# Will this change to a Trainium2 kernel pass its check?

The kernel runs 3 model parts in a row (falcon, hunyuan, whisper) on the 8 cores of one Trainium2 chip. It is written with Tile and Bass and kept as a source tree under src/, which a build step joins into one file. The check builds it, runs it in the instruction-level simulator with the race detector on, and compares the outputs with a reference. The source before the change passes.

## The change

~~~diff
--- a/src/common/layout.py
+++ b/src/common/layout.py
@@ -12,13 +12,13 @@
     h2=64 * KB,
     x2=80 * KB,
     mix_src=88 * KB,
-    x=92 * KB, xn=100 * KB, h=108 * KB, w_qkv=124 * KB, v=148 * KB, ka=153 * KB, qa=161 * KB, pt=169 * KB,
-    mix=181 * KB, junk=182 * KB,
+    x=92 * KB, xn=100 * KB, h=108 * KB, w_qkv=124 * KB, v=148 * KB, ka=153 * KB, qa=157 * KB, alibi=161 * KB,
+    p=171 * KB, pt=179 * KB, mix=187 * KB,
     w_up2=92 * KB, w_up3=108 * KB, w_down1=124 * KB, w_down2=140 * KB, recv=156 * KB, part=168 * KB,
     rest=181 * KB,
 )
 FALCON_KEPT = [(189 * KB, SHARED[0])]
-FALCON_BANKS = dict(acc=(0, 1), s0=(2,), s1=(3,), st=(4,), pv=(6, 7))
+FALCON_BANKS = dict(acc=(0, 1), s0=(2, 4), s1=(3, 5), t=(6,), pv=(7,), d0=(2,), d1=(3,))
 R4 = 0
 R0 = R4 + 24640
 R5 = R0 + 32768
--- a/src/falcon/attention.py
+++ b/src/falcon/attention.py
@@ -1,102 +1,86 @@
-from src.common.base import ALU, BF, F32, MASKED, P, block
+from src.common.base import ALU, ACTF, BF, F32, MASKED, P, block
 from src.common.evacuate import ACT, DVE, copy, shift
 from src.common.exchange import Move
-from src.common.ordering import no_order
-from src.common.planner import Later, act_us, mm_us
-from src.common.softmax import divide_by_sums, exp_shifted, row_max
+from src.common.planner import Later, act_us, dve_us, mm_us
+from src.common.softmax import divide_by_sums
 from src.common.tensor import chain, turn
 from src.common.topology import NEAR_ENGINES, other_die, same_die
 from src.falcon.config import DH, HC, NB
+from src.falcon.constants import REACH
 def plan_attention(k, j, mix_src):
     nc, tag = k.nc, f"att{j}"
     q, keys = block(j), (j + 1) * P
     op = lambda name, ways, deps, prio, **kw: k.op(f"{tag}.{name}", ways, deps, 10 + j + prio, scope=tag, **kw)
-    m8 = k.next("m8", [P, HC], F32, 2)
-    m8a = k.next("m8a", [P, HC], F32, 2)
-    maxed = []
-    for pair in range(2):
-        for lo in range(0, keys, 512):
-            n = min(512, keys - lo)
-            s = [Later(lambda e=e: k.acc(f"s{e}")) for e in range(2)]
-            def pe(pair=pair, lo=lo, n=n, s=s):
-                for e in range(2):
-                    nc.tensor.matmul(
-                        s[e].open()[:, :n], lhsT=k.qa[:, pair, e, q], rhs=k.ka[:, pair, e, lo : lo + n],
-                        start=True, stop=True,
-                    )
-            deps = [k.q_done[j]] + [k.k_done[b] for b in range(lo // P, (lo + n) // P)] + k.ready_alibi
-            sc = op(f"s{pair}.{lo}", {"pe": (mm_us(n, 2), pe)}, deps, 0.5, opens=("s0", "s1"))
-            last = lo + n == keys
-            for e in range(2):
-                h = 2 * pair + e
-                def dve(h=h, e=e, lo=lo, n=n, s=s, last=last):
-                    if not last:
-                        row_max(nc, m8a[:, h : h + 1], s[e][:, :n])
-                        return
-                    junk, writer = k.junk.pop(0)
-                    one = nc.vector.tensor_tensor_reduce(
-                        junk[:, :n], s[e][:, :n], k.mask_q[:, 512 - n :], scale=1.0,
-                        scalar=(m8a[:, h : h + 1] if lo else MASKED), op0=ALU.add, op1=ALU.max,
-                        accum_out=m8[:, h : h + 1],
-                    )
-                    if writer is not None:
-                        no_order(k.tc, one, writer, "junk is never read")
-                    k.junk.append((junk, one.ins.name))
-                d = op(f"max{h}.{lo}", {"dve": (0.1 + n / 960.0, dve)}, [sc], 0.1, closes=[(sc, f"s{e}")])
-                if last:
-                    maxed.append(d)
-    mc = k.m_cols[j % 2]
+    cuts = [(max(0, keys - 512), keys)] + ([(0, keys - 512)] if keys > 512 else [])
+    low = [k.next(f"low{n}", [P, HC], F32, 2) for n in range(len(cuts))]
+    bias = [low[0]] + [k.next("bias", [P, HC], F32, 2) for _ in cuts[1:]]
     small = Later(lambda: k.acc("pv", (P, 512), F32, name="small"))
-    def cols():
-        nc.vector.tensor_scalar(
-            mc[:].rearrange("p a (b c) -> p a b c", b=2)[:, :, ::-1, 0], m8[:].rearrange("p (a b) -> p a b", a=2),
-            -1.0, None, ALU.mult,
-        )
     def small_bf(lo):
         return small.tile[:, lo : lo + P].bitcast(BF).rearrange("p (a b) -> p a b", a=2)
     def weighted():
         return small.tile[:, P : P + HC * (DH + 1)].rearrange("p (h e) -> p h e", h=HC)
-    def turn_max():
-        small.open()
-        for pair in range(2):
-            turn(nc, [(small_bf(0)[:, pair, :], mc[:, pair, :])], k.ident)
-    def put(engine):
-        for e, r in ((0, slice(64, 67)), (1, slice(0, 3))):
-            copy(nc, engine, k.qa[r, :, e, q], small_bf(0)[r])
-    a = op("cols", {"dve": (0.1, cols)}, maxed, 0.3)
-    b = op("turn_max", {"pe": (mm_us(P, 2), turn_max)}, [a], 0.1, opens="pv")
-    c = op("aux_q", {"dve": (0.55, lambda: put(DVE)), "act": (0.8, lambda: put(ACT))}, [b], 0.1)
-    pv_done = []
+    first, pv_done = None, []
     for pair in range(2):
-        pts = Later(lambda: k.next("pt", [P, 2, NB, P], BF, 3))
-        exps = []
-        for b0 in range(0, j + 1, 4):
-            nb = min(4, j + 1 - b0)
-            st = Later(lambda: k.acc("st", (P, 2, 4, P)))
-            def pe(pair=pair, b0=b0, nb=nb, st=st):
-                t = st.open()
+        heads, found, tiles = slice(2 * pair, 2 * pair + 2), [], []
+        for n, (lo, hi) in enumerate(cuts):
+            s, width = [Later(lambda e=e: k.acc(f"s{e}")) for e in range(2)], hi - lo
+            def pe(pair=pair, lo=lo, hi=hi, s=s):
                 for e in range(2):
-                    for i in range(nb):
-                        b = b0 + i
-                        nc.tensor.matmul(
-                            t[:, e, i, :], lhsT=k.ka[:, pair, e, block(b)], rhs=k.qa[:, pair, e, q],
-                            start=True, stop=(b < j),
-                        )
-                        if b == j:
-                            nc.tensor.matmul(t[:, e, i, :], lhsT=k.ident[:], rhs=k.mask_t[:], start=False, stop=True)
-            def act(b0=b0, nb=nb, st=st, pts=pts):
-                t = pts.tile if b0 else pts.open()
-                exp_shifted(nc, t[:, :, b0 : b0 + nb, :], st[:, :, :nb, :], 0.125)
-            cost = mm_us(P, 2 * nb + (2 if b0 + nb > j else 0))
-            sc = op(f"st{pair}.{b0}", {"pe": (cost, pe)}, [c], 0.2, opens="st")
-            exps.append(op(f"exp{pair}.{b0}", {"act": (act_us(2 * nb * P), act)}, [sc], 0.2, closes=[sc]))
+                    rows = slice(64 * e, 64 * e + 64)
+                    nc.tensor.matmul(
+                        s[e].open()[:, : hi - lo], lhsT=k.qa[rows, pair, q], rhs=k.ka[rows, pair, lo:hi],
+                        start=True, stop=True,
+                    )
+            ready = [k.q_done[j], *(k.k_done[b] for b in range(lo // P, hi // P)), *k.ready_alibi, k.scored]
+            sc = k.scored = op(f"s{pair}.{lo}", {"pe": (mm_us(width), pe)}, ready, 0.5, opens=("s0", "s1"))
+            tiles.append((sc, s))
+            end = REACH if n == 0 else 512
+            def least(e, n=n, pair=pair, s=s, table=slice(end - width, end)):
+                h, at = 2 * pair + e, s[e][:, : table.stop - table.start]
+                nc.vector.tensor_tensor_reduce(
+                    at, at, k.alibi[:, h, table], scale=1.0, scalar=-MASKED, op0=ALU.add, op1=ALU.min,
+                    accum_out=low[n][:, h : h + 1],
+                )
+            for e in range(2):
+                dve = lambda e=e, least=least: least(e)
+                found.append(op(f"low{2 * pair + e}.{lo}", {"dve": (0.1 + width / 960.0, dve)}, [sc], 0.1))
+        if len(cuts) > 1:
+            def both(heads=heads):
+                far = k.apart[:, j - 4, heads]
+                nc.vector.tensor_tensor(low[1][:, heads], low[1][:, heads], far, ALU.add)
+                nc.vector.tensor_tensor(low[0][:, heads], low[0][:, heads], low[1][:, heads], ALU.min)
+                nc.vector.tensor_tensor(bias[1][:, heads], low[0][:, heads], far, ALU.subtract)
+            found = [op(f"both{pair}", {"dve": (0.2, both)}, found, 0.1)]
+        for e in range(2):
+            h, p = 2 * pair + e, Later(lambda: k.next("p", [P, NB * P], BF, 4))
+            exps = []
+            for n, (lo, hi) in enumerate(cuts):
+                def act(n=n, lo=lo, hi=hi, e=e, h=h, p=p, s=tiles[n][1]):
+                    nc.scalar.activation(p.opened()[:, lo:hi], s[e][:, : hi - lo], ACTF.Exp, bias=bias[n][:, h : h + 1], scale=-1.0)
+                free = k.p_read[-4:-3]
+                ready = found if len(cuts) > 1 else [found[e]]
+                exps.append(op(f"exp{h}.{lo}", {"act": (act_us(hi - lo), act)}, [*ready, *free], 0.2, closes=[(tiles[n][0], f"s{e}")]))
             k.last_exp = exps[-1]
-        def weigh(pair=pair, pts=pts):
-            for h in (2 * pair, 2 * pair + 1):
-                e, o = h % 2, weighted()
-                chain(nc, o[:, h, :], [(pts[:, e, b, :], k.v[:, b, h, :]) for b in range(j + 1)])
-        us, values = mm_us(DH + 1, 2 * (j + 1)), [k.v_done[b] for b in range(j + 1)]
-        pv_done.append(op(f"pv{pair}", {"pe": (us, weigh)}, [*exps, *values], 0.0))
+            t = Later(lambda: k.acc("t", (P, NB, P), BF, name="turned"))
+            def turn_p(p=p, t=t):
+                return turn(nc, [(t.opened()[:, b, :], p[:, block(b)]) for b in range(j + 1)], k.ident)
+            a = op(f"turn{h}", {"pe": (mm_us(P, j + 1), turn_p)}, exps, 0.2, opens="t")
+            k.p_read.append(a)
+            pt = Later(lambda: k.next("pt", [P, NB, P], BF, 4))
+            out = lambda engine, pt=pt, t=t: copy(nc, engine, pt.open()[:, : j + 1, :], t[:, : j + 1, :])
+            ways = {
+                "dve": (0.08 + dve_us(keys, 2), lambda out=out: out(DVE)), "act": (act_us(keys), lambda out=out: out(ACT)),
+            }
+            b = op(f"turned{h}", ways, [a, *k.pt_read[-4:-3]], 0.1, closes=[a])
+            def weigh(h=h, pt=pt):
+                small.opened()
+                return chain(nc, weighted()[:, h, :], [(pt[:, n, :], k.v[:, n, h, :]) for n in range(j + 1)])
+            opens = None if first else "pv"
+            us, values = mm_us(DH + 1, j + 1), [k.v_done[n] for n in range(j + 1)]
+            c = op(f"pv{h}", {"pe": (us, weigh)}, [b, *values, first], 0.0, opens=opens)
+            first = first or c
+            k.pt_read.append(c)
+            pv_done.append(c)
     mix = k.next("mix", [P, HC, DH], BF, 2)
     def divide():
         divide_by_sums(nc, mix[:], weighted(), k.next("rec", [P, HC], F32, 2)[:])
@@ -108,7 +92,7 @@
             shift(nc, engine, mix_src[:, j % 2, f, :], small_bf(0)[:, f, :], k.vec("b_v", f))
     d = op("divide", {"dve": (0.75, divide)}, pv_done, 0.0)
     e = op("turn_mix", {"pe": (mm_us(P, 2), turn_mix)}, [d], 0.0)
-    return op("mix", {"act": (0.6, lambda: out(ACT)), "dve": (0.5, lambda: out(DVE))}, [e], 0.0, closes=[b])
+    return op("mix", {"act": (0.6, lambda: out(ACT)), "dve": (0.5, lambda: out(DVE))}, [e], 0.0, closes=[first])
 def plan_exchange_mix(k, s, mix_src, deps):
     def plan(rank):
         place = lambda to: k.mix_in[s][:, rank ^ to, :, :]
--- a/src/falcon/constants.py
+++ b/src/falcon/constants.py
@@ -1,11 +1,9 @@
 from concourse import bass
-import numpy as np
-from src.common.base import ACTF, ALU, BF, F32, P
-from src.common.constants import causal_mask
+from src.common.base import ALU, BF, F32, MASKED, P
 from src.common.evacuate import DVE, copy
 from src.common.planner import Later, mm_us
 from src.common.stream import Load
-from src.common.tensor import chain, warm
+from src.common.tensor import warm
 from src.common.vectors import Stack, on_all_partitions
 from src.falcon.config import HC, KD, T
 def plan_constants(k):
@@ -14,8 +12,8 @@
         k.consts.make_identity()
         k.consts.minus_half(nc.gpsimd)
     def warm_up(count):
-        junk = k.acc("st", (P, 2, 4, P), name="warm_up")
-        warm(nc, count, [junk[:, n % 2, n // 2, :] for n in range(8)], k.ident)
+        junk = k.acc("t", (P, 4, P), name="warm_up")
+        warm(nc, count, [junk[:, n, :] for n in range(4)], k.ident)
     k.keep_warm = lambda name, count, after, prio: op(
         name, {"pe": (mm_us(P, count), lambda: warm_up(count))}, [k.ready_ident, *after], prio
     )
@@ -58,64 +56,45 @@
     c = k.op("cols_" + names[0], {"dve": (0.2, lambda: copy(nc, DVE, out[:], turned[:]))}, [t], prio, closes=[t])
     for name in names:
         k.ready_vec[name] = c
-def plan_zero_scores(k):
-    nc, op = k.nc, k.op
-    k.ka = k.at("ka", [P, 2, 2, T], BF, "ka")
-    k.qa = k.at("qa", [P, 2, 2, T], BF, "qa")
-    def zero_ka(n):
-        return lambda: nc.gpsimd.memset(k.ka[:, n // 4, n // 2 % 2, n % 2 * T // 2 : (n % 2 + 1) * T // 2], 0.0)
-    def zero_qa(pair):
-        src = k.ident[:].unsqueeze(1).broadcast_to((P, 2 * T // P, P))
-        dst = k.qa[:, pair, :, :].rearrange("p e (a b) -> p (e a) b", b=P)
-        return lambda: nc.scalar.activation(dst, src, ACTF.Copy, scale=0.0)
-    piece = lambda n, deps: op(f"zero_ka{n}", {"pool": (0.46, zero_ka(n))}, [k.ready_ident, *deps], prio=0.7)
-    k.zeroed = [piece(n, []) for n in range(4)]
-    k.zeroed += [op(f"zero_qa{n}", {"act": (1.9, zero_qa(n))}, [k.ready_ident], prio=0.1) for n in range(2)]
-    k.zero_rest = lambda after: k.zeroed.extend(piece(n, [after]) for n in range(4, 8))
+def plan_scaled_vector(k, name, of, width, factor, prio):
+    out = k.keep(name, [P, width])
+    tile, at = k.vectors[of]
+    emit = lambda: k.nc.vector.tensor_scalar(out[:], tile[:, at : at + width], factor, None, ALU.mult)
+    k.vectors[name] = (out, 0)
+    k.ready_vec[name] = k.op(name, {"dve": (0.1, emit)}, [k.ready_vec[of]], prio)
+REACH = 640
+def plan_scores(k):
+    k.ka = k.at("ka", [P, 2, T], BF, "ka")
+    k.qa = k.at("qa", [P, 2, T], BF, "qa")
+    k.scored, k.p_read, k.pt_read = None, [], []
 def plan_alibi(k, after):
     nc, op = k.nc, k.op
-    k.mask_t = k.keep("mask_t", [P, P], BF)
-    k.mask_q = k.keep("mask_q", [P, 512], BF)
-    slope = k.keep("slope", [P, HC], BF)
-    k.m_cols = [k.keep(f"m_cols{n}", [P, 2, P], BF) for n in range(2)]
-    rows = np.zeros((3, T), np.float32)
-    rows[0] = 1.0
-    rows[1] = np.arange(T) // P * P
-    rows[2] = np.arange(T) % P
-    const = nc.inline_tensor(rows, name="alibi_rows")
-    def key_rows():
-        rows = ((0, slice(64, 67)), (1, slice(0, 3)))
-        parts = [(k.ka[r, pair, e, :], const[:, :]) for pair in range(2) for e, r in rows]
-        k.stream.plain(Load(k.ka, parts, nc.gpsimd))
-    def mask_t():
-        nc.gpsimd.memset(k.mask_t[:], 0.0)
-        causal_mask(nc, k.mask_t[:], keys_on_partitions=True)
-    def mask_q():
-        nc.gpsimd.memset(k.mask_q[:], 0.0)
-        causal_mask(nc, k.mask_q[:, 3 * P :])
-    def columns():
-        for mc in k.m_cols:
-            nc.vector.memset(mc[:], 0.0)
-            for at in (1, 2):
-                dst = mc[:].rearrange("p a (b c) -> p a b c", b=2)[:, :, ::-1, at]
-                nc.vector.tensor_scalar(dst, slope[:].rearrange("p (a b) -> p a b", a=2), 8.0, None, ALU.mult)
-    consts = Later(lambda: k.acc("acc", (P, 2), F32, name="aux_c"))
-    def turn():
-        t = consts.open()
-        for pair in range(2):
-            chain(nc, t[:, pair : pair + 1], [(k.m_cols[0][:, pair, :], k.ident[:, 0:1])])
-    col = k.keep("aux_c_sb", [P, 2])
-    def fill(pair, e):
-        r = (slice(64, 67), slice(0, 3))[e]
-        row = k.qa[r, pair, e, :]
-        return lambda: nc.vector.tensor_scalar(row, row, col[r, pair : pair + 1], None, ALU.add)
+    slope, ramp = k.keep("slope", [P, HC], BF), k.keep("ramp", [P, 4])
+    k.alibi = k.at("alibi", [P, HC, REACH], F32)
+    k.apart = k.keep("apart", [P, 4, HC])
+    minus = k.keep("minus_slope", [P, HC])
+    def count():
+        nc.gpsimd.iota(k.alibi[:, 0, :], pattern=[[1, REACH]], base=-512, channel_multiplier=0, allow_small_or_imprecise_dtypes=True)
+        nc.gpsimd.iota(ramp[:], pattern=[[P, 4]], base=0, channel_multiplier=0, allow_small_or_imprecise_dtypes=True)
+    def slopes():
+        nc.vector.tensor_scalar(minus[:], slope[:], -1.0, None, ALU.mult)
+    def scale(h):
+        return lambda: nc.gpsimd.tensor_scalar(k.alibi[:, h, :], k.alibi[:, 0, :], minus[:, h : h + 1], None, ALU.mult)
+    def mask():
+        own = k.alibi[:, :, 512:]
+        nc.gpsimd.affine_select(
+            out=own, in_=own, compare_op=ALU.is_ge, fill=-MASKED, base=0, pattern=[[0, HC], [-1, P]], channel_multiplier=1
+        )
+    def far():
+        for n in range(4):
+            nc.vector.tensor_scalar(k.apart[:, n, :], slope[:], ramp[:, n : n + 1], None, ALU.mult)
     load = lambda: k.stream.plain(on_all_partitions(k, slope, ["slope"], HC), queue=nc.gpsimd)
     sl = op("slope", {"pool": (1.0, load)}, [k.ready_ident], prio=0.6, lag=3.0)
-    kr = op("key_rows", {"pool": (2.4, key_rows)}, [*k.zeroed, after], prio=2, lag=3.0)
-    ma = [op(f.__name__, {"pool": (1.6, f)}, [after], prio=2) for f in (mask_t, mask_q)]
-    co = op("m_cols", {"dve": (0.85, columns)}, [sl, after], prio=3)
-    tu = op("turn_aux_c", {"pe": (0.2, turn)}, [co, k.ready_ident], prio=3, opens="acc")
-    cc = op("aux_c", {"dve": (0.1, lambda: copy(nc, DVE, col[:], consts[:]))}, [tu], prio=3, closes=[tu])
-    fi = [op(f"fill_qa{p}{e}", {"dve": (0.5, fill(p, e))}, [cc, *k.zeroed], prio=3) for p in range(2) for e in range(2)]
-    k.ready_alibi = [kr, *ma, *fi]
+    c = op("alibi_count", {"pool": (1.4, count)}, [k.ready_ident, after], prio=2)
+    m = op("minus_slope", {"dve": (0.1, slopes)}, [sl, after], prio=3)
+    last = c
+    for h in (3, 2, 1, 0):
+        last = op(f"alibi{h}", {"pool": (1.1, scale(h))}, [m, last], prio=2)
+    masked = op("alibi_mask", {"pool": (0.8, mask)}, [last], prio=2)
+    k.ready_alibi = [masked, op("apart", {"dve": (0.3, far)}, [sl, c], prio=3)]
 
--- a/src/falcon/down.py
+++ b/src/falcon/down.py
@@ -57,9 +57,9 @@
     rest = k.at("rest", [P, DC], F32, f"rest{s}", plus=s * 2 * KB)
     add = lambda: nc.vector.tensor_tensor(rest[:], k.x2[s][:], k.b_down[:], ALU.add)
     k.down_base[s] = got = k.ops(tag)(f"{tag}.base", {"dve": (0.6, add)}, [k.hid_ready[s][0]], 50 + s)
-    for i, bank in ((1, "acc"), (2, "s0"), (3, "acc")):
+    for i, bank in ((1, "acc"), (2, "d0"), (3, "acc")):
         k.added[s] = got = _plan_for_peer(k, s, i, bank, rest, [got])
-    return _plan_own(k, s, "s1", rest, [got])
+    return _plan_own(k, s, "d1", rest, [got])
 def make_outbuf(k):
     k.outbuf = [Rows(k.at("outbuf", [P, 8, DC], BF, f"outbuf{s}", plus=8 * s * KB)) for s in range(NS)]
     k.own = [k.at("own", [P, DC], BF, f"own{s}", plus=s * KB) for s in range(NS - 1)] + [k.outbuf[NS - 1][:, 0, :]]
--- a/src/falcon/ln1.py
+++ b/src/falcon/ln1.py
@@ -5,7 +5,7 @@
 from src.common.planner import Later, act_us, mm_us
 from src.common.stream import Load
 from src.falcon.config import D, EPS, KD
-from src.falcon.constants import plan_alibi, plan_vectors
+from src.falcon.constants import plan_alibi, plan_scaled_vector, plan_vectors
 from src.falcon.qkv import plan_kq, plan_loads_qkv, plan_v
 def plan_rstd(k, name, stats, after, prio):
     nc = k.nc
@@ -106,12 +106,12 @@
         return k.turned
     at = normalize(0, (("s0", "dve"), ("s1", "act")))
     k.keep_warm("warm_k", 8, [k.turned], 19.9)
-    k.zero_rest(k.x_done[0])
     plan_vectors(k, ("b_k", "b_q", "b_v"), 0.5, 0.9, k.ready_ident, at[KD - 1])
+    plan_scaled_vector(k, "nb_q", "b_q", 2, -0.125, 0.9)
     turned = normalize_share("q", 4, k.h_mid, 0.6, at[0], 11.0)
     plan_alibi(k, after=turned)
     project(0, at, after=k.keep_warm("warm_q", 16, [turned], 0.6))
-    at = normalize(1, (("pv", "dve"), ("pv", "act")), after=turned)
+    at = normalize(1, (("t", "dve"), ("pv", "act")), after=turned)
     project(1, at)
     normalize_share("h", 8, k.h_in, 2.5, at[0], 15.0)
     for n in (1, 2, 3):
--- a/src/falcon/plan.py
+++ b/src/falcon/plan.py
@@ -5,7 +5,7 @@
 from src.common.topology import arms
 from src.falcon.attention import plan_attention, plan_exchange_mix
 from src.falcon.config import DC, KD, NB, NS
-from src.falcon.constants import plan_constants, plan_zero_scores
+from src.falcon.constants import plan_constants, plan_scores
 from src.falcon.down import make_outbuf, plan_down, plan_gather, plan_load_w_down, plan_store, store_ops
 from src.falcon.ln1 import plan_ln1_qkv
 from src.falcon.oproj import plan_ln2, plan_loads_o, plan_o_proj
@@ -21,10 +21,9 @@
     k.stats2 = [RowStats(k.st2[s][:], k.keep(f"ln2_sums{s}", [P, 3])) for s in range(NS)]
     k.exchange.open(Block([k.h_mid, k.h_in, *k.mix_in, *k.h2, *k.st2], 21))
     plan_constants(k)
-    plan_zero_scores(k)
+    plan_scores(k)
     plan_ln1_qkv(k)
     plan_loads_o(k)
-    k.junk = [(k.at("junk", [P, 512], BF, f"junk{n}", plus=n * KB), None) for n in range(2)]
     mix_src = [k.at("mix_src", [P, 2, 2, P], BF, f"mix_src{s}", plus=s * KB) for s in range(NS)]
     mixed = [plan_attention(k, j, mix_src[j // 2]) for j in range(NB)]
     sent = [plan_exchange_mix(k, s, mix_src[s], mixed[2 * s : 2 * s + 2]) for s in range(NS)]
--- a/src/falcon/qkv.py
+++ b/src/falcon/qkv.py
@@ -1,5 +1,5 @@
 from src.common.base import BF, P, block
-from src.common.evacuate import ACT, DVE, copy, shift
+from src.common.evacuate import ACT, DVE, copy, scale_shift
 from src.common.layout import KB
 from src.common.planner import Later, act_us, dve_us, mm_us
 from src.common.weights import Weight, rows_along
@@ -19,7 +19,7 @@
     k.op("v_ones", {"dve": (0.1, lambda: nc.vector.memset(k.v[:, :, :, DH], 1.0))}, prio=0)
 def plan_kq(k, n, name, rhs, cols, deps, prio, after=None):
     nc = k.nc
-    bias, dst = {"w_k": ("b_k", k.ka), "w_q": ("b_q", k.qa)}[name]
+    bias, dst, factor = {"w_k": ("b_k", k.ka, 1.0), "w_q": ("nb_q", k.qa, -0.125)}[name]
     size = cols.stop - cols.start
     acc = Later(lambda: k.acc("acc", (P, 2, 256), name="kq"))
     step = 4 if size > P else 8
@@ -32,18 +32,17 @@
     parts = [part(f, lo) for f in range(2) for lo in range(0, KD, step)]
     first, last = k.plan.accumulate("acc", parts, prio, after, f"qkv{n}")
     k.last_pe = last
-    halves = [(e, slice(64 * e, 64 * e + 64)) for e in range(2)]
     def out(name, fs, deps, closes=()):
         def run(engine):
-            outs = [(dst[r, f, e, cols], acc[r, f, :size], k.vec(bias, f)[r]) for f in fs for e, r in halves]
-            return [shift(nc, engine, *one) for one in outs][-1]
+            outs = [(dst[:, f, cols], acc[:, f, :size], factor, k.vec(bias, f)) for f in fs]
+            return [scale_shift(nc, engine, *one) for one in outs][-1]
         ways = {
-            "act": (2 * len(fs) * act_us(size, True), lambda: run(ACT)),
-            "dve": (2 * len(fs) * (0.15 + dve_us(size)), lambda: run(DVE)),
+            "act": (len(fs) * act_us(size, True), lambda: run(ACT)),
+            "dve": (len(fs) * (0.15 + dve_us(size)), lambda: run(DVE)),
         }
         if n < 2:
             del ways["dve"]
-        return k.op(name, ways, [*deps, k.ready_vec[bias], *k.zeroed], 9, closes=closes, scope=f"qkv{n}")
+        return k.op(name, ways, [*deps, k.ready_vec[bias]], 9, closes=closes, scope=f"qkv{n}")
     if n < 2:
         half = out(f"{name[2]}{n}.out0", (0,), [last])
         return out(f"{name[2]}{n}.out1", (1,), [last, half], [first])
--- a/src/hunyuan/ahead.py
+++ b/src/hunyuan/ahead.py
@@ -154,7 +154,7 @@
     ready = op("alloc", {"dve": (1.4, alloc)}, [f.down_pe[3, 3]], 4, scope="h_alloc")
     out = {}
     for tt in range(NT):
-        tag, where = f"qkv{tt}", ("s0", "s1")[tt % 2]
+        tag, where = f"qkv{tt}", ("d0", "d1")[tt % 2]
         at = lambda what, engine, us, emit, deps, prio, tag=tag, **kw: op(
             f"h_{tag}.{what}", {engine: (us, emit)}, deps, prio, scope="h_" + tag, **kw)
         qk, vv = Later(lambda: f.acc("acc", (128, 2, SL), name="qk")), Later(lambda w=where: f.acc(w, (128, SL), name="vv"))
~~~

## Review

The change adds p and alibi, moves pt, deals out the PSUM banks anew and drops the zeroing of ka and qa. Which lines of src/ define acc, opened, at, next and keep, and which use FALCON_BANKS?

~~~text
$ grep -rnE 'FALCON_BANKS|FALCON_KEPT|def (acc|opened|open|at|next|keep|op|ops|scale_shift|shift|copy|turn|chain|warm|block|divide_by_sums|dve_us|act_us|mm_us)\b|class Later|MASKED =|ready_alibi|zeroed' src
src/hunyuan/attention.py:57:    def shift(n, maxima):
src/common/evacuate.py:3:def copy(nc, engine, out, in_):
src/common/evacuate.py:5:def shift(nc, engine, out, in_, bias):
src/common/evacuate.py:9:def scale_shift(nc, engine, out, in_, scale, bias):
src/common/base.py:8:MASKED = -(2.0**100)
src/common/base.py:12:def block(i, n=1):
src/common/arena.py:33:    def next(self):
src/common/arena.py:41:    def next(self):
src/common/arena.py:50:    def at(self, key, shape, dtype, name=None, plus=0):
src/common/arena.py:52:    def keep(self, name, shape, dtype, frame=None):
src/common/tensor.py:1:def chain(nc, out, pairs, first=True, last=True):
src/common/tensor.py:9:def turn(nc, moves, ident):
src/common/tensor.py:14:def warm(nc, n, outs, operand):
src/common/vectors.py:17:    def turn(self, k, ps):
src/common/layout.py:20:FALCON_KEPT = [(189 * KB, SHARED[0])]
src/common/layout.py:21:FALCON_BANKS = dict(acc=(0, 1), s0=(2,), s1=(3,), st=(4,), pv=(6, 7))
src/common/layout.py:79:    for kept in (FALCON_KEPT, HUNYUAN_KEPT + EARLY, WHISPER_KEPT + WHISPER_EARLY):
src/common/layout.py:84:    _apart("hunyuan's first weights beside falcon's down phase", down + FALCON_KEPT + first + _of(HUNYUAN, part66=288))
src/common/layout.py:87:    _apart("hunyuan's modulation beside falcon's up phase", up + FALCON_KEPT + mods)
src/common/exchange.py:32:    def open(self, block):
src/common/context.py:30:    def keep(self, name, shape, dtype=F32, frame=None):
src/common/context.py:34:    def warm(self, n, bank, operand):
src/common/context.py:36:    def next(self, key, shape, dtype, n):
src/common/softmax.py:10:def divide_by_sums(nc, out, pv, rec):
src/common/planner.py:2:def mm_us(n, count=1):
src/common/planner.py:4:def act_us(n, scaled=False):
src/common/planner.py:6:def dve_us(n, rate=1):
src/common/planner.py:17:class Later:
src/common/planner.py:20:    def open(self):
src/common/planner.py:23:    def opened(self):
src/common/planner.py:36:    def op(self, name, ways, deps=(), prio=0, opens=None, closes=(), lag=SEM_US, pace=None, scope=None):
src/falcon/constants.py:72:    k.zeroed = [piece(n, []) for n in range(4)]
src/falcon/constants.py:73:    k.zeroed += [op(f"zero_qa{n}", {"act": (1.9, zero_qa(n))}, [k.ready_ident], prio=0.1) for n in range(2)]
src/falcon/constants.py:74:    k.zero_rest = lambda after: k.zeroed.extend(piece(n, [after]) for n in range(4, 8))
src/falcon/constants.py:103:    def turn():
src/falcon/constants.py:114:    kr = op("key_rows", {"pool": (2.4, key_rows)}, [*k.zeroed, after], prio=2, lag=3.0)
src/falcon/constants.py:119:    fi = [op(f"fill_qa{p}{e}", {"dve": (0.5, fill(p, e))}, [cc, *k.zeroed], prio=3) for p in range(2) for e in range(2)]
src/falcon/constants.py:120:    k.ready_alibi = [kr, *ma, *fi]
src/falcon/attention.py:27:            deps = [k.q_done[j]] + [k.k_done[b] for b in range(lo // P, (lo + n) // P)] + k.ready_alibi
src/falcon/context.py:5:from src.common.layout import FALCON, FALCON_BANKS, FALCON_KEPT
(45 lines in all)
~~~

The grep placed Later and op in src/common/planner.py, the kept span and the banks in src/common/layout.py lines 20 and 21, and layout checks at lines 79, 84 and 87. How do open, opened, opens and closes choose the order of emission, and does anything in the planner limit a bank that has two slots?

~~~text
$ cat -n src/common/planner.py | sed -n '1,80p'
1	from src.common.ordering import under, wait_for
2	def mm_us(n, count=1):
3	    return count * max(n / 1950.0 + 0.0005, 0.026)
4	def act_us(n, scaled=False):
5	    return (0.27 if scaled else 0.18) + n / 1200.0
6	def dve_us(n, rate=1):
7	    return 0.07 + n / (960.0 * rate)
8	SEM_US = 0.12
9	class Op:
10	    __slots__ = ("name", "ways", "deps", "prio", "opens", "closes", "lag", "end", "seq", "engine", "last", "pace")
11	    def __init__(self, name, ways, deps, prio, opens, closes, lag, seq, pace):
12	        self.name, self.ways, self.prio, self.lag = name, ways, prio, lag
13	        self.opens = (opens,) if isinstance(opens, str) else opens or ()
14	        self.closes = [c if isinstance(c, tuple) else (c, c.opens[0]) for c in closes]
15	        self.deps = [d for d in (*deps, pace) if d is not None]
16	        self.seq, self.end, self.engine, self.last, self.pace = seq, None, None, None, pace
17	class Later:
18	    def __init__(self, make):
19	        self.make, self.tile = make, None
20	    def open(self):
21	        self.tile = self.make()
22	        return self.tile
23	    def opened(self):
24	        return self.open() if self.tile is None else self.tile
25	    def __getitem__(self, key):
26	        return self.tile[key]
27	class Planner:
28	    def __init__(self, tc, exchange, banks):
29	        self.tc, self.nc, self.exchange, self.ops = tc, tc.nc, exchange, []
30	        self.clock = {"sp": 0.9}
31	        self.slots, self.turn, self.log = {}, {}, []
32	        for tag, n in banks.items():
33	            self.add_banks(tag, n)
34	    def add_banks(self, tag, n):
35	        self.slots[tag], self.turn[tag] = [0.0] * n, 0
36	    def op(self, name, ways, deps=(), prio=0, opens=None, closes=(), lag=SEM_US, pace=None, scope=None):
37	        if scope:
38	            ways = {engine: (us, under(self.nc, scope, emit)) for engine, (us, emit) in ways.items()}
39	        one = Op(name, ways, deps, prio, opens, list(closes), lag, len(self.ops), pace)
40	        self.ops.append(one)
41	        return one
42	    def accumulate(self, tag, steps, prio, after=None, scope=None):
43	        first = prev = None
44	        for name, us, emit, deps in steps:
45	            opens = tag if first is None else None
46	            prev = self.op(name, {"pe": (us, emit)}, [prev or after, *deps], prio, opens=opens, scope=scope)
47	            first = first or prev
48	        return first, prev
49	    def load(self, name, mbytes, emit, deps=(), prio=0, pace=None):
50	        return self.op(name, {"sp": (mbytes / 0.29, emit)}, deps, prio, lag=2.3, pace=pace)
51	    def send(self, name, emit, deps, prio, lag):
52	        return self.op(name, {"pool": (0.5, emit)}, deps, prio, lag=lag, scope=name)
53	    def settle(self, name, group, sent, us, prio):
54	        a = self.op(name + ".wait", {name: (us, lambda: None)}, [sent], lag=0.0)
55	        return self.op(name, {"pool": (0.1, lambda: self.exchange.settle(group))}, [a], prio, scope=name)
56	    def _start(self, o, eng):
57	        ready = 0.0
58	        for d in o.deps:
59	            ready = max(ready, d.end + (d.lag if d.engine != eng else 0.0))
60	        for tag in o.opens:
61	            slot = self.slots[tag][self.turn[tag]]
62	            if slot is None:
63	                return None
64	            ready = max(ready, slot)
65	        return max(ready, self.clock.get(eng, 0.0))
66	    def _pick(self, avail):
67	        first, able = {}, {}
68	        for o in avail:
69	            found = [(s + cost, s, eng) for eng, (cost, _) in o.ways.items() if (s := self._start(o, eng)) is not None]
70	            if found:
71	                _, start, eng = min(found)
72	                able.setdefault(eng, []).append((start, o))
73	                first[eng] = min(first.get(eng, start), start)
74	        assert able, "planner: every available op waits for a PSUM bank, such as " + avail[0].name
75	        eng = min(first, key=first.get)
76	        start, o = min(
77	            ((start, o) for start, o in able[eng] if start <= first[eng] + 0.02), key=lambda so: (so[1].prio, so[1].seq)
78	        )
79	        return o, eng, start
80	    def run(self):
~~~

Which byte ranges do the FALCON regions and the kept tiles take?

~~~text
$ cat -n src/common/layout.py | sed -n '1,80p'
1	KB = 1024
2	END = 207 * KB + 512
3	SHARED = (209920, END)
4	FALCON = dict(
5	    w_up0=0, w_up1=16 * KB,
6	    x_late=0,
7	    h_in=16 * KB,
8	    w_o=32 * KB,
9	    mix_in=48 * KB,
10	    outbuf=32 * KB,
11	    own=76 * KB,
12	    h2=64 * KB,
13	    x2=80 * KB,
14	    mix_src=88 * KB,
15	    x=92 * KB, xn=100 * KB, h=108 * KB, w_qkv=124 * KB, v=148 * KB, ka=153 * KB, qa=161 * KB, pt=169 * KB,
16	    mix=181 * KB, junk=182 * KB,
17	    w_up2=92 * KB, w_up3=108 * KB, w_down1=124 * KB, w_down2=140 * KB, recv=156 * KB, part=168 * KB,
18	    rest=181 * KB,
19	)
20	FALCON_KEPT = [(189 * KB, SHARED[0])]
21	FALCON_BANKS = dict(acc=(0, 1), s0=(2,), s1=(3,), st=(4,), pv=(6, 7))
22	R4 = 0
23	R0 = R4 + 24640
24	R5 = R0 + 32768
25	E1 = R5 + 13824
26	R2 = E1 + 21440
27	R1 = R2 + 34144
28	R3 = R1 + 30976
29	E2 = R3 + 16896
30	E3 = E2 + 23904
31	HUNYUAN = dict(
32	    wmodA=156 * KB, wmodB=167 * KB, cond=180 * KB, silt=180 * KB + 352, sil=180 * KB + 384, part66=180 * KB + 416,
33	    bm01r=R2 + 11264, wqkv=R2 + 16896, bqkvr=R2 + 28512, hrows=R2 + 29920,
34	    bqkv=R2 - 1056, sq=R2 - 1568, ss=R2 - 1184, hT=R2, zn=R2 + 30048, z=R3 + 5632,
35	    w_o=R1, w_cq=R0, w_co=R2, qT=R4, kT=R4 + 3072, V=R4 + 6144, pt=R4 + 8288, mix=R4 + 22112,
36	    memx=R3, wckv=R5 + 8192,
37	    p=R4, cpt=R4 + 4096, mix2=R4 + 7168, mix2T=R4 + 9984, q2=R4 + 12096, x2b=R4 + 13632, csq=R4 + 15744,
38	    qc=R5, cT=R5 + 3072, x2rows=R5 + 5184, rall=R5 + 8000, x2tok=R5 + 11072, cAll=R3,
39	    w_up=R1, part=R1 + 16896, w_down=R0, gate=R0 + 16896, hid=R0 + 22528,
40	    t4=R4, o=R4 + 5632, xb=R4 + 7168, u3=R4 + 17856, recv0=R1 + 25344, outg0=R1 + 28160, recv=R2, outg=R2 + 16896,
41	)
42	EARLY = [(E1, R2 - 1568), (E2, E3)]
43	HUNYUAN_KEPT = [(E3, SHARED[0])]
44	HUNYUAN_BANKS = dict(
45	    condT=(5,), modps=(6, 7), b01ps=(5,), bqkvps=(6,), turnh=(4,),
46	    tp=(4, 5, 6, 7),
47	    e=(0, 2),
48	    xot=(1, 2), mxt=(3,), acc=(0, 1, 2),
49	    cacc=(0, 1), cs=(3, 4, 7, 3, 0, 1, 4, 7), css=(2,), ctp=(5,), cpv=(6,), m2t=(2,), coacc=(0, 1, 7),
50	    mean=(3,), var=(4,), gps=(6, 7, 6), bps=(5,), xps=(6, 7),
51	    up=(0, 1, 2, 3, 4, 5), dn=(6, 7, 6, 0, 1, 2) + (0, 1) * 6,
52	)
53	WHISPER = dict(
54	    mem0=R1 + 16896, mem1=R1 + 19456, mem2=R1 + 22016,
55	    memT=R1, w_up=R0, w_down=R2, w_coO=R0 + 22528, w_coC=R0 + 25088,
56	)
57	WHISPER_EARLY = [(E1, R2), (E2, E3), (R4 + 9280, R4 + 17856)]
58	WHISPER_BESIDE = [(R3, E2), (R1 + 7680, R1 + 16896), (R5, R5 + 11072), (R4 + 17856, R0), (R0 + 31744, R5),
59	                  (R0 + 16896, R0 + 22528), (R2 + 16896, R2 + 19712)]
60	WHISPER_BEHIND = [(R1 + 16896, R1 + 25344), (R0 + 26368, R0 + 31744), (R0 + 12800, R0 + 16896), (R4, R4 + 9280),
61	                  (R2 + 12800, R2 + 16896), (R2 + 19712, R1)]
62	WHISPER_KEPT = WHISPER_BESIDE + WHISPER_BEHIND
63	WHISPER_BANKS = dict(
64	    lnA=(5,), hT=(7, 5), b_qkv=(2,), xres=(3,), qk=(6,), v=(7,),
65	    qkT=(5,), qkcT=(7,), s=(6, 5, 7), sPT=(6,), smix=(5,),
66	    ahead=(2, 0, 1), memT=(0, 1), kv=(2, 3, 4), kv_late=(6, 7),
67	    x=(5, 6), gram=(7,),
68	    cqrows=(0,), cqgb=(5,), cq=(7,), cqT=(7,), cqcT=(5,),
69	    cs=(0, 3), PT=(0, 3, 1, 4), norm=(0,), co=(2,), coc=(5,),
70	    upgb=(4,), x2t=(7,), up=(0, 1, 2, 3, 4), dn=(7, 5, 0), ln3=(6,), red=(4,),
71	)
72	def _apart(what, spans):
73	    spans = sorted(spans)
74	    for (_, end), (start, _) in zip(spans, spans[1:]):
75	        assert end <= start, (what, end, start)
76	def _of(places, **sizes):
77	    return [(places[key], places[key] + size) for key, size in sizes.items()]
78	def check():
79	    for kept in (FALCON_KEPT, HUNYUAN_KEPT + EARLY, WHISPER_KEPT + WHISPER_EARLY):
80	        _apart("spans of a layer", kept + [SHARED])
~~~

The planner lines show that an op with opens does not start before the slot at its turn is free, and layout.py gives mix_src 88 KB and kept tiles from 189 KB. The change adds p and alibi, moves pt and mix and deals out banks 4 to 7 anew, and the score table may be misaligned with apart. Which lines use bank tags, slopes, sizes or these regions?

~~~text
$ grep -rnE '"(s0|s1|st|pv|d0|d1|t|s)"|"slope|slope"|^(T|NB|HC|DH|DC|NS|S|HD|D|KD)\b.*=|ready_vec\[|add_banks|HUNYUAN_BANKS|\.at\("(rest|part|recv|h_in|x2|pt|mix|w_down|w_up|v|xn|x)"|qa\b|ka\b|junk|mask_[tq]|last_exp' src/falcon
src/falcon/down.py:41:    part = k.at("part", [P, DC], BF, f"part{s}_{i}", plus=(3 * s + i - 1) * DC * 2)
src/falcon/down.py:57:    rest = k.at("rest", [P, DC], F32, f"rest{s}", plus=s * 2 * KB)
src/falcon/down.py:60:    for i, bank in ((1, "acc"), (2, "s0"), (3, "acc")):
src/falcon/down.py:62:    return _plan_own(k, s, "s1", rest, [got])
src/falcon/config.py:2:T, D, FF = 1024, 2048, 8192
src/falcon/config.py:4:NB = T // P
src/falcon/config.py:5:KD = D // P
src/falcon/config.py:6:NS = 4
src/falcon/config.py:7:HC = 4
src/falcon/config.py:9:DC = D // 4
src/falcon/config.py:16:        "b_q": (EVERY,), "b_k": (EVERY,), "b_v": (EVERY,), "slope": (EVERY,),
src/falcon/constants.py:17:        junk = k.acc("st", (P, 2, 4, P), name="warm_up")
src/falcon/constants.py:18:        warm(nc, count, [junk[:, n % 2, n // 2, :] for n in range(8)], k.ident)
src/falcon/constants.py:45:        k.ready_vec[name] = ready
src/falcon/constants.py:55:    turned = Later(lambda: k.acc("s1", (P, rows.height), BF, name="cols_t"))
src/falcon/constants.py:57:    t = k.op("turn_" + names[0], {"pe": (0.2, turn)}, [*loads, k.ready_ident, turn_after], prio, opens="s1")
src/falcon/constants.py:60:        k.ready_vec[name] = c
src/falcon/constants.py:63:    k.ka = k.at("ka", [P, 2, 2, T], BF, "ka")
src/falcon/constants.py:64:    k.qa = k.at("qa", [P, 2, 2, T], BF, "qa")
src/falcon/constants.py:65:    def zero_ka(n):
src/falcon/constants.py:66:        return lambda: nc.gpsimd.memset(k.ka[:, n // 4, n // 2 % 2, n % 2 * T // 2 : (n % 2 + 1) * T // 2], 0.0)
src/falcon/constants.py:67:    def zero_qa(pair):
src/falcon/constants.py:69:        dst = k.qa[:, pair, :, :].rearrange("p e (a b) -> p (e a) b", b=P)
src/falcon/constants.py:71:    piece = lambda n, deps: op(f"zero_ka{n}", {"pool": (0.46, zero_ka(n))}, [k.ready_ident, *deps], prio=0.7)
src/falcon/constants.py:73:    k.zeroed += [op(f"zero_qa{n}", {"act": (1.9, zero_qa(n))}, [k.ready_ident], prio=0.1) for n in range(2)]
src/falcon/constants.py:77:    k.mask_t = k.keep("mask_t", [P, P], BF)
src/falcon/constants.py:78:    k.mask_q = k.keep("mask_q", [P, 512], BF)
src/falcon/constants.py:79:    slope = k.keep("slope", [P, HC], BF)
src/falcon/constants.py:88:        parts = [(k.ka[r, pair, e, :], const[:, :]) for pair in range(2) for e, r in rows]
src/falcon/constants.py:89:        k.stream.plain(Load(k.ka, parts, nc.gpsimd))
src/falcon/constants.py:90:    def mask_t():
src/falcon/constants.py:91:        nc.gpsimd.memset(k.mask_t[:], 0.0)
src/falcon/constants.py:92:        causal_mask(nc, k.mask_t[:], keys_on_partitions=True)
src/falcon/constants.py:93:    def mask_q():
src/falcon/constants.py:94:        nc.gpsimd.memset(k.mask_q[:], 0.0)
src/falcon/constants.py:95:        causal_mask(nc, k.mask_q[:, 3 * P :])
src/falcon/constants.py:110:        row = k.qa[r, pair, e, :]
src/falcon/constants.py:112:    load = lambda: k.stream.plain(on_all_partitions(k, slope, ["slope"], HC), queue=nc.gpsimd)
src/falcon/constants.py:113:    sl = op("slope", {"pool": (1.0, load)}, [k.ready_ident], prio=0.6, lag=3.0)
src/falcon/constants.py:115:    ma = [op(f.__name__, {"pool": (1.6, f)}, [after], prio=2) for f in (mask_t, mask_q)]
(75 lines in all)
~~~

The planner lines show that a slot is taken in turn, but placement and release of tiles lie elsewhere; grep named src/common/arena.py for next, at and keep. Where is a tile placed over older bytes, or on a bank with two tags such as s0 and d0 on bank 2?

~~~text
$ cat -n src/common/arena.py | sed -n '1,80p'
1	from src.common.base import bytes_of
2	from src.common.layout import END
3	BANK = 2048
4	class Arena:
5	    def __init__(self, tc, stack):
6	        self.sbuf = stack.enter_context(tc.sbuf_pool(name="arena", bufs=1))
7	        self.psum = stack.enter_context(tc.psum_pool(name="banks", bufs=1))
8	        self.serial = 0
9	    def _name(self, name):
10	        self.serial += 1
11	        return f"{name}_{self.serial}"
12	    def tile(self, name, shape, dtype, offset):
13	        assert offset + bytes_of(shape, dtype) <= END, (name, shape, offset)
14	        return self.sbuf.tile(list(shape), dtype, name=self._name(name), offset=offset)
15	    def bank(self, name, shape, dtype, bank):
16	        return self.psum.tile(list(shape), dtype, name=self._name(name), offset=BANK * bank)
17	class Frame:
18	    def __init__(self, arena, spans):
19	        self.arena, self.spans = arena, [list(span) for span in spans]
20	    def take(self, size):
21	        for span in self.spans:
22	            if span[0] + size <= span[1]:
23	                span[0] += size
24	                return span[0] - size
25	        raise MemoryError(f"{size} bytes, left: {self.spans}")
26	    def tile(self, name, shape, dtype):
27	        return self.arena.tile(name, shape, dtype, self.take(bytes_of(shape, dtype)))
28	class Ring:
29	    def __init__(self, arena, name, shape, dtype, offset=0, n=1, banks=None):
30	        self.arena, self.name, self.shape, self.dtype = arena, name, shape, dtype
31	        self.offset, self.banks, self.turn = offset, banks, 0
32	        self.n = n if banks is None else len(banks)
33	    def next(self):
34	        k, self.turn = self.turn % self.n, self.turn + 1
35	        if self.banks is not None:
36	            return self.arena.bank(self.name, self.shape, self.dtype, self.banks[k])
37	        return self.arena.tile(self.name, self.shape, self.dtype, self.offset + k * bytes_of(self.shape, self.dtype))
38	class Turns:
39	    def __init__(self, tiles):
40	        self.tiles, self.turn = tiles, 0
41	    def next(self):
42	        self.turn += 1
43	        return self.tiles[(self.turn - 1) % len(self.tiles)]
44	class Memory:
45	    def __init__(self, arena, places, kept, banks, **frames):
46	        self.arena, self.places, self.banks = arena, places, banks
47	        self.kept = Frame(arena, kept)
48	        self.frames = {name: Frame(arena, spans) for name, spans in frames.items()}
49	        self.taken = dict.fromkeys(banks, 0)
50	    def at(self, key, shape, dtype, name=None, plus=0):
51	        return self.arena.tile(name or key, shape, dtype, self.places[key] + plus)
52	    def keep(self, name, shape, dtype, frame=None):
53	        return self.frame(frame).tile(name, shape, dtype)
54	    def frame(self, name):
55	        return self.kept if name is None else self.frames[name]
56	    def ring(self, key, shape, dtype, n=1, frame=None):
57	        if key in self.banks:
58	            return Ring(self.arena, key, shape, dtype, banks=self.banks[key])
59	        if key in self.places:
60	            return Ring(self.arena, key, shape, dtype, self.places[key], n)
61	        return Ring(self.arena, key, shape, dtype, self.frame(frame).take(n * bytes_of(shape, dtype)), n)
62	    def bank(self, key, shape, dtype, at=None, name=None):
63	        if at is None:
64	            banks = self.banks[key]
65	            at = banks[self.taken[key] % len(banks)]
66	            self.taken[key] += 1
67	        return self.arena.bank(name or key, shape, dtype, at)
~~~

The planner lines shown end at run, line 80, so the assignment of slots on closing was not shown. In which order does run emit ops, and when is a PSUM slot marked free again, given that s0 and s1 now have two slots each?

~~~text
$ cat -n src/common/planner.py | sed -n '80,130p'
80	    def run(self):
81	        waits, users, avail, held = {}, {}, [], {}
82	        for o in self.ops:
83	            pending = [d for d in o.deps if d.end is None]
84	            for d in pending:
85	                users.setdefault(d, []).append(o)
86	            if pending:
87	                waits[o] = len(pending)
88	            else:
89	                avail.append(o)
90	        self.ops = []
91	        while avail:
92	            o, eng, start = self._pick(avail)
93	            avail.remove(o)
94	            for tag in o.opens:
95	                turn = self.turn[tag]
96	                held[o, tag], self.slots[tag][turn] = turn, None
97	                self.turn[tag] = (turn + 1) % len(self.slots[tag])
98	            cost, emit = o.ways[eng]
99	            o.engine, o.end = eng, start + cost
100	            self.clock[eng] = o.end
101	            self.log.append((start, o.end, eng, o.name))
102	            o.last = emit()
103	            if o.pace:
104	                wait_for(self.tc, o.last, o.pace.last, "pacing")
105	            for opener, tag in o.closes:
106	                assert (opener, tag) in held, f"planner: {o.name} closes {opener.name}, which holds no bank"
107	                self.slots[tag][held.pop((opener, tag))] = o.end + SEM_US
108	            for u in users.get(o, ()):
109	                waits[u] -= 1
110	                if not waits[u]:
111	                    del waits[u]
112	                    avail.append(u)
113	        assert not waits, "planner: unreachable ops, such as " + next(iter(waits)).name
114	def in_order(words, jobs):
115	    for word in words.split():
116	        jobs[word[0]](*map(int, word[1:]))
117	class Background:
118	    def __init__(self, stream, units, clash, mark):
119	        self.stream, self.units, self.clash, self.mark = stream, units, clash, mark
120	        self.evacuate, self.pending = None, ""
121	        self.loads = []
122	    def run(self, names, load=True):
123	        for name in names.split():
124	            assert not self.clash(self.pending, name), (self.pending, name)
125	            with self.stream.nc.named_scope("bg_" + name):
126	                after = self.units.pop(name)()
127	            self.settle()
128	            self.evacuate, self.pending = after, name
129	            if self.loads and load:
130	                self.stream.behind([self.loads.pop(0)], self.mark())
~~~

Those lines answer: arena.py places tiles at fixed offsets, Planner.run emits by availability and frees a slot on closing. Open hazards: warm_up on t without opens, p and pt reuse order, qa/ka and alibi bytes, d0 and d1 beside s0 and s1, alibi against apart. How does normalize in ln1.py hold t against warm_q, and what closes it?

~~~text
$ cat -n src/falcon/ln1.py | sed -n '46,125p'
46	        )
47	        k.turned = t
48	        half, prev = per // 2, None
49	        us = {"act": act_us(P, True), "dve": 0.27}[engine]
50	        for first in (lo, lo + half):
51	            prev = op(
52	                f"evac{tag}.{first}",
53	                {engine: (half * us, lambda out_of=out_of, first=first: out_of(first))},
54	                [t, k.ready_vec[gains[0]], prev], prio, closes=[t] if first > lo else (),
55	            )
56	            for d in range(first, first + half):
57	                out[d] = prev
58	    return out
59	def plan_ln1_qkv(k):
60	    nc = k.nc
61	    k.k_done, k.q_done, k.v_done, k.x_done = {}, {}, {}, {}
62	    x, loaded = {}, {}
63	    def load_local(b, parts, prio):
64	        x[b] = k.at("x", [P, D], BF, f"x{b}", plus=b * 4 * KB)
65	        ops = []
66	        for i in range(parts):
67	            def emit(c=slice(i * D // parts, (i + 1) * D // parts)):
68	                load = Load(x[b][:], [(x[b][:, c], k.ins["x"][block(b), c])])
69	                return k.stream.plain(load) if parts > 1 else k.stream.section(f"x{b}", [[load]])
70	            ops.append(k.load(f"x{b}.{i}", 0.5 / parts, emit, prio=prio))
71	        loaded[b] = [ops[i * parts // 4] for i in range(4)]
72	    def load_shared(tag, plus, first, per, queue):
73	        x[tag] = k.at("x_late", [P, D], BF, f"x{tag}", plus=plus)
74	        def emit():
75	            row = (k.core.on(queue) // per + first) * P
76	            k.stream.section(f"x{tag}", [[Load(x[tag][:], [(x[tag][:], k.ins["x"][bass.ds(row, P), :])], queue)]])
77	        return emit
78	    load_local(0, 2, 0.1)
79	    plan_loads_qkv(k)
80	    emit = load_shared("q", 0, 2, 4, nc.scalar)
81	    loaded["q"] = [k.op("xq", {"act": (0.5, emit)}, [k.ready_pid_act], -0.5, lag=4.5)] * 4
82	    load_local(1, 1, 0.2)
83	    loaded["h"] = [k.load("xh", 0.5, load_shared("h", 4 * KB, 4, 2, nc.sync), prio=0.5)] * 4
84	    h0 = k.at("h", [P, 2, KD, P], BF, "h0")
85	    share, k.x_read = {}, []
86	    def normalize(b, ways, after=None):
87	        xn, normed = plan_ln1_block(k, b, x[b], loaded[b], b, after=after)
88	        k.x_done[b] = normed
89	        return plan_turn(k, b, xn, normed, lambda d: h0[:, b, d, :], ("g_a", "b_a"), b + 0.5, ways)
90	    def project(b, at, after=None):
91	        cols, src = block(b), lambda d: h0[:, b, d, :]
92	        k.k_done[b] = plan_kq(k, b, "w_k", src, cols, at, 20 + b)
93	        k.q_done[b] = plan_kq(k, b, "w_q", src, cols, at, 20 + b, after)
94	        if b == 0:
95	            after = k.keep_warm("warm_v", 16, [k.last_pe], 20.4)
96	        k.v_done[b] = plan_v(k, b, src, at, 20.5 + b, after, bank=f"s{b}")
97	    def normalize_share(tag, n, into, prio, after, lag):
98	        xn, normed = plan_ln1_block(k, tag, x[tag], loaded[tag], prio, chunks=n, after=after)
99	        own = k.at("x_late", [P, n, P], BF, "own_" + tag, plus={"q": 8, "h": 10}[tag] * KB)
100	        gains = ("g_a" + tag, "b_a" + tag)
101	        at = plan_turn(k, tag, xn, normed, lambda d: own[:, d, :], gains, prio, (("s0", "act"),))
102	        def send():
103	            k.exchange.broadcast(into[:], own[:].rearrange("p d t -> p (d t)"), tag, repeat="R p f -> S p R f")
104	        share[tag] = k.send(f"send_{tag}", send, list(set(at.values())), prio, lag)
105	        k.x_read.append(k.settle(f"settle_{tag}", tag, share[tag], 22.0, 8.5))
106	        return k.turned
107	    at = normalize(0, (("s0", "dve"), ("s1", "act")))
108	    k.keep_warm("warm_k", 8, [k.turned], 19.9)
109	    k.zero_rest(k.x_done[0])
110	    plan_vectors(k, ("b_k", "b_q", "b_v"), 0.5, 0.9, k.ready_ident, at[KD - 1])
111	    turned = normalize_share("q", 4, k.h_mid, 0.6, at[0], 11.0)
112	    plan_alibi(k, after=turned)
113	    project(0, at, after=k.keep_warm("warm_q", 16, [turned], 0.6))
114	    at = normalize(1, (("pv", "dve"), ("pv", "act")), after=turned)
115	    project(1, at)
116	    normalize_share("h", 8, k.h_in, 2.5, at[0], 15.0)
117	    for n in (1, 2, 3):
118	        sent = share["q" if n == 1 else "h"]
119	        at = {d: sent for d in range(KD)}
120	        if n == 1:
121	            src = k.h_mid[:].rearrange("p (b h) (d t) -> p b h d t", b=2, t=P)
122	        else:
123	            src = k.h_in[:, 4 * n - 8 : 4 * n - 4, :].rearrange("p (b h) (d t) -> p b h d t", b=2, t=P)
124	        per = 4 if n == 1 else 8
125	        rhs = lambda d, src=src, per=per: src[:, :, d // per, d % per, :]
~~~

Line 54 closes the turn's bank with the second half's evacuation; in config.py T is 1024 and NB is T // P. By the diff the slopes enter through alibi and apart, and warm_up allocates t without a slot. Which lines anywhere in src/ call keep_warm or use banks t, s0, s1, st, pv, d0 or d1?

~~~text
$ grep -rnE 'keep_warm|acc\(.?f?"(s0|s1|st|pv|d0|d1|t)"|opens=.*"(s0|s1|st|pv)"|"st"|"s0"|"s1"|"pv"|k\.acc =|def acc|banks=|BANKS' src
src/hunyuan/attention.py:63:        st, tag = Later(lambda: k.bank("e", [128, 2, 512], F32, name="st")), f"h_exp{n}{pair}"
src/hunyuan/attention.py:67:        pv, tag, last = Later(lambda: k.bank("tp", [128, 3, E + 1], F32, name="pv")), f"h_pv{n}", None
src/hunyuan/ahead.py:157:        tag, where = f"qkv{tt}", ("s0", "s1")[tt % 2]
src/hunyuan/context.py:3:from src.common.layout import EARLY, HUNYUAN, HUNYUAN_BANKS, HUNYUAN_KEPT
src/hunyuan/context.py:7:        memory = Memory(program.arena, HUNYUAN, HUNYUAN_KEPT, HUNYUAN_BANKS, early=EARLY)
src/whisper/plan.py:5:from src.whisper.context import core_registers, keep_warm
src/whisper/plan.py:50:    run, warm = k.bg.run, lambda n, bank=4: keep_warm(k, n, bank)
src/whisper/plan.py:98:    bg, run, warm = k.bg, k.bg.run, lambda n, bank: keep_warm(k, n, bank)
src/whisper/plan.py:153:    keep_warm(k, 6, 6)
src/whisper/plan.py:155:    co_projection(k, lambda: keep_warm(k, 2, 3))
src/whisper/plan.py:159:    keep_warm(k, 4, 6)
src/whisper/plan.py:163:    keep_warm(k, 6, 5)
src/whisper/context.py:4:from src.common.layout import WHISPER, WHISPER_BANKS, WHISPER_EARLY, WHISPER_KEPT
src/whisper/context.py:10:        memory = Memory(program.arena, WHISPER, WHISPER_KEPT, WHISPER_BANKS, early=WHISPER_EARLY)
src/whisper/context.py:19:def keep_warm(k, n, bank):
src/common/arena.py:29:    def __init__(self, arena, name, shape, dtype, offset=0, n=1, banks=None):
src/common/arena.py:58:            return Ring(self.arena, key, shape, dtype, banks=self.banks[key])
src/common/tensor.py:5:def accumulate(nc, slots):
src/common/layout.py:21:FALCON_BANKS = dict(acc=(0, 1), s0=(2,), s1=(3,), st=(4,), pv=(6, 7))
src/common/layout.py:44:HUNYUAN_BANKS = dict(
src/common/layout.py:63:WHISPER_BANKS = dict(
src/common/planner.py:42:    def accumulate(self, tag, steps, prio, after=None, scope=None):
src/falcon/down.py:60:    for i, bank in ((1, "acc"), (2, "s0"), (3, "acc")):
src/falcon/down.py:62:    return _plan_own(k, s, "s1", rest, [got])
src/falcon/constants.py:17:        junk = k.acc("st", (P, 2, 4, P), name="warm_up")
src/falcon/constants.py:19:    k.keep_warm = lambda name, count, after, prio: op(
src/falcon/constants.py:55:    turned = Later(lambda: k.acc("s1", (P, rows.height), BF, name="cols_t"))
src/falcon/constants.py:57:    t = k.op("turn_" + names[0], {"pe": (0.2, turn)}, [*loads, k.ready_ident, turn_after], prio, opens="s1")
src/falcon/attention.py:28:            sc = op(f"s{pair}.{lo}", {"pe": (mm_us(n, 2), pe)}, deps, 0.5, opens=("s0", "s1"))
src/falcon/attention.py:49:    small = Later(lambda: k.acc("pv", (P, 512), F32, name="small"))
src/falcon/attention.py:67:    b = op("turn_max", {"pe": (mm_us(P, 2), turn_max)}, [a], 0.1, opens="pv")
src/falcon/attention.py:75:            st = Later(lambda: k.acc("st", (P, 2, 4, P)))
src/falcon/attention.py:91:            sc = op(f"st{pair}.{b0}", {"pe": (cost, pe)}, [c], 0.2, opens="st")
src/falcon/context.py:5:from src.common.layout import FALCON, FALCON_BANKS, FALCON_KEPT
src/falcon/context.py:9:        super().__init__(program, "falcon", 0, Memory(program.arena, FALCON, FALCON_KEPT, FALCON_BANKS))
src/falcon/context.py:10:        self.plan = Planner(self.tc, self.exchange, {tag: len(banks) for tag, banks in FALCON_BANKS.items()})
src/falcon/context.py:12:    def acc(self, tag, shape=(P, 512), dtype=F32, name=None):
src/falcon/ln1.py:95:            after = k.keep_warm("warm_v", 16, [k.last_pe], 20.4)
src/falcon/ln1.py:101:        at = plan_turn(k, tag, xn, normed, lambda d: own[:, d, :], gains, prio, (("s0", "act"),))
src/falcon/ln1.py:107:    at = normalize(0, (("s0", "dve"), ("s1", "act")))
(46 lines in all)
~~~

The ln1.py lines show the calls for warm_q and warm_v; by the diff keep_warm gives its op no opens, while normalize(1) moves its first turn onto t. By the diff, cut 1 ends at table column 512 while apart holds 128 times j-4 slopes, a likely mismatch for j of 4 to 6. Do printed lines in reference.py show what slope multiplies, and its size?

~~~text
$ grep -rnE 'slope|alibi|softmax|tril|2\.0 ?\*\*|rtol|atol|math\.sqrt|DH|head' reference.py
3:2. One HunyuanDiT-style layer on 768 patches: shift, scale and gate from a condition vector, per-head norms, attention over 256 text tokens.
36:        "falcon_slope": (2.0 ** (-8.0 * jnp.arange(1, 33, dtype=jnp.float32) / 32)).astype(jnp.bfloat16),
104:def _falcon(x, g_a, b_a, w_q, b_q, w_k, b_k, w_v, b_v, w_o, b_o, g_m, b_m, w_up, b_up, w_down, b_down, slope):
105:    x, g_a, b_a, w_q, b_q, w_k, b_k, w_v, b_v, w_o, b_o, g_m, b_m, w_up, b_up, w_down, b_down, slope = (a.astype(jnp.float32) for a in (x, g_a, b_a, w_q, b_q, w_k, b_k, w_v, b_v, w_o, b_o, g_m, b_m, w_up, b_up, w_down, b_down, slope))
112:    s = s - slope.reshape(32, 1, 1, 1) * jnp.abs(gap).astype(jnp.float32)
114:    mix = jnp.einsum("kgtr,rke->tkge", jax.nn.softmax(s, axis=-1), val).reshape(1024, 2048)
135:    mix = jnp.einsum("kgtr,rke->tkge", jax.nn.softmax(s, axis=-1), val).reshape(768, 1408)
144:    mix = jnp.einsum("kgtr,rke->tkge", jax.nn.softmax(s, axis=-1), val).reshape(768, 1408)
164:    mix = jnp.einsum("kgtr,rke->tkge", jax.nn.softmax(s, axis=-1), val).reshape(96, 1280)
172:    mix = jnp.einsum("kgtr,rke->tkge", jax.nn.softmax(s, axis=-1), val).reshape(96, 1280)
183:def reference(falcon_x, falcon_g_a, falcon_b_a, falcon_w_q, falcon_b_q, falcon_w_k, falcon_b_k, falcon_w_v, falcon_b_v, falcon_w_o, falcon_b_o, falcon_g_m, falcon_b_m, falcon_w_up, falcon_b_up, falcon_w_down, falcon_b_down, falcon_slope, hunyuan_mem, hunyuan_cond, hunyuan_w_mod, hunyuan_b_mod, hunyuan_w_q, hunyuan_
184:    y0 = _falcon(falcon_x, falcon_g_a, falcon_b_a, falcon_w_q, falcon_b_q, falcon_w_k, falcon_b_k, falcon_w_v, falcon_b_v, falcon_w_o, falcon_b_o, falcon_g_m, falcon_b_m, falcon_w_up, falcon_b_up, falcon_w_down, falcon_b_down, falcon_slope)
~~~

The earlier grep showed hunyuan ahead.py at line 157 taking s0 and s1 in falcon's banks, and HUNYUAN_BANKS puts condT and b01ps on bank 5, now also falcon's s1. Which work does ahead.py start beside falcon, on which banks, and after which falcon op?

~~~text
$ cat -n src/hunyuan/ahead.py | sed -n '20,99p'
20	def receive(k):
21	    k.mods = k.keep("mods", [128, 8, 6 * KT])
22	    k.modT = k.keep("modT", [128, 4 * KT])
23	    return [k.mods]
24	def plan_mods(k, f, free):
25	    op, load = f.plan.op, f.plan.load
26	    k.start()
27	    k.part = k.at("part66", [128, 6 * KT], F32)
28	    a = load("h_cond", 0.1, lambda: load_cond(k), free, prio=1.6)
29	    a = op("h_silu", {"pe": (0.3, lambda: cond_columns(k))}, [a], 39, scope="h_silu")
30	    a = op("h_silu.tanh", {"act": (0.4, lambda: silu_tanh(k))}, [a, f.hid_ready[0][0]], 8, scope="h_silu")
31	    silu = op("h_silu.mult", {"dve": (0.7, lambda: silu_multiply(k))}, [a], 8, scope="h_silu")
32	    done, beside = [], [f.up_read[s][q] for s in range(4) for q in range(4)][1:15]
33	    for n in range(3):
34	        cell, tag = {}, f"h_mods{n}"
35	        cols = [slice(t, D, KT) for t in range(KT)] if n == 0 else [block(j) for j in range(KT)]
36	        def loads(n=n, cell=cell):
37	            cell["w"], plan = plan_wmod(k, ("wmodA", "wmodB")[n % 2], 2 * n * D, 2 * D, pieces=2)
38	            return [k.stream.plain(one) for one in plan][0]
39	        def multiply(half, i, cols=cols, cell=cell):
40	            if half + i == 0:
41	                cell["ps"] = k.bank("modps", [128, 2 * KT, 2], F32)
42	            mod_multiply(k, cell["ps"], cell["w"], cols, half, i)
43	        def total(n=n, cell=cell):
44	            k.nc.vector.tensor_reduce(k.part[:, 22 * n:22 * n + 22], cell["ps"][:], AXX, ALU.add)
45	        pace = f.up_read[1][n - 1] if n else None
46	        one = load(tag + ".load", 1.0, loads, [*free, *done[:n - 1]], prio=1.65, pace=pace)
47	        for j, (half, i) in enumerate(((0, 0), (0, 1), (1, 0), (1, 1))):
48	            pe, behind = (lambda half=half, i=i, multiply=multiply: multiply(half, i)), beside[5 * n + j]
49	            one = op(f"{tag}.{j}", {"pe": (0.3 if n else 0.65, pe)}, [one, silu, behind], 39, scope="h_mods")
50	        done.append(one)
51	        op(tag + ".sum", {"dve": (0.3, total)}, [one], 8, scope="h_mods")
52	def plan_ahead(k, f, loaded, gather_last, store_last):
53	    op, send = f.plan.op, f.plan.send
54	    f.plan.add_banks("tp", len(k.memory.banks["tp"]))
55	    alloc_stats(k)
56	    def run(name, steps, deps, prio):
57	        for n, (engine, us, emit) in enumerate(steps):
58	            deps = [op(f"{name}.{n}", {engine: (us, emit)}, deps, prio, scope="h_" + name)]
59	        return deps[0]
60	    def at_once(name, steps, deps, prio):
61	        emit = lambda: [emit() for _, _, emit in steps]
62	        first = op(name, {steps[0][0]: (steps[0][1], emit)}, deps, prio, scope="h_" + name)
63	        return op(name + ".rest", {name: (sum(us + SEM_US for _, us, _ in steps[1:]), lambda: None)}, [first])
64	    k.mod01 = k.keep("mod01", [128, 22])
65	    gather = lambda: k.exchange.broadcast(k.mods[:], k.part[:], "all", repeat="R p t -> S p R t")
66	    sent = send("send_mods", gather, [], 6, 8.0)
67	    table = lambda: k.nc.scalar.preload_act_table_set("natural_log_exp_and_others")
68	    op("h_table", {"act": (1.3, table)}, [f.hid_ready[3][3]], 8, scope="h_table")
69	    vectors = at_once("vectors", early_vector_steps(k), [loaded], 50.4)
70	    heads = at_once("heads", head_vector_steps(k), [vectors], 50.4)
71	    bias = at_once("bias", bias_steps(k), [heads], 50.4)
72	    finish = lambda: mod_finish(k, k.mods[:, :, 0:2 * KT], k.mod01[:], k.b01[:])
73	    mod = run("mod", [("dve", 0.7, finish)], [sent, vectors], 50.5)
74	    applied = []
75	    for tt in range(NT):
76	        stats = run(f"stats{tt}", stats_steps(k, tt), [f.here[tt // 2]], 51.0 + tt // 2)
77	        apply = lambda tt=tt: ln_apply(k, tt)
78	        applied.append(run(f"apply{tt}", [("dve", 0.6, apply)], [stats, *f.stored[tt // 2]], 51.1 + tt // 2))
79	    turned = {}
80	    for t0 in range(0, NT, 2):
81	        steps, deps, tag = turn_steps(k, t0, t0 + 1), [mod, *applied[t0:t0 + 2]], f"turn{t0}"
82	        turned[t0 // 2] = []
83	        for n in range(0, len(steps), 2):
84	            (pe, us, emit), (engine, us_out, out) = steps[n:n + 2]
85	            first = op(f"{tag}.{n}", {pe: (us, emit)}, deps, 52.5 + 0.1 * t0, opens="tp", scope="h_" + tag)
86	            done = op(f"{tag}.{n}.out", {engine: (us_out, out)}, [first], 4, closes=[first], scope="h_" + tag)
87	            turned[t0 // 2].append(done)
88	    heads_out = plan_qkv(k, f, op, turned, bias)
89	    settled = f.settle("settle_parts", "all", f.copied[3, 3], 9.0, 8.5)
90	    loads = plan_loads(k, f, turned[NT // 2 - 1], settled)
91	    gained = plan_text_kv(k, op, loads["text"], settled)
92	    opened = op("h_open", {"pool": (0.9, lambda: open_first(k, f.outbuf[3]))}, [f.finished, f.here[2], sent, settled], 4, scope="h_open")
93	    shared = send("h_share", lambda: text_share(k), [opened, gained], 4, 8.0)
94	    gathered = send("gather3", gather_last, [shared], 6, 8.0)
95	    def store():
96	        hold(k.nc.sync, k.Vall[:])
97	        store_last()
98	    op("h_store3", {"sp": (3.5, store)}, [gathered, loads["w_cq"]], 70)
99	    plan_late(k, op, loads["text"], sent)
~~~

The printed ln1.py lines begin inside plan_turn's body, after the lines that open the bank, so they did not show how it takes its bank. In plan_turn, does the op open the bank at its turn and close it only after the last evacuation, so that warm_up could land in between?

~~~text
$ cat -n src/falcon/ln1.py | sed -n '10,47p'
10	def plan_rstd(k, name, stats, after, prio):
11	    nc = k.nc
12	    a = k.op(name + "_ve", {"dve": (0.1, lambda: stats.add_eps(nc, EPS))}, [after], prio)
13	    power = lambda: stats.rstd_by_pool(nc, k.consts.minus_half(nc.gpsimd))
14	    return k.op(name, {"pool": (0.6, power)}, [a, k.ready_ident], prio)
15	def plan_ln1_block(k, tag, x, loaded, prio, chunks=KD, after=None):
16	    nc, op = k.nc, k.ops(f"ln1_{tag}")
17	    stats = RowStats.on(k.next("ln1_st", [P, 27], F32, 2), 4)
18	    key, plus = {0: ("xn", 0), 1: ("xn", 4 * KB), "q": ("x_late", 12 * KB), "h": ("x_late", 14 * KB)}[tag]
19	    xn = k.at(key, [P, P, chunks], BF, f"xn_{tag}", plus=plus)
20	    def add(i):
21	        return lambda: stats.add(nc, i, x[:, i * 512 : (i + 1) * 512])
22	    done = [op(f"stats{tag}.{i}", {"dve": (0.6, add(i))}, [loaded[i], after], prio) for i in range(4)]
23	    ag = op(f"aggr{tag}", {"dve": (0.27, lambda: stats.combine(nc))}, done, prio)
24	    ready = plan_rstd(k, f"rs{tag}", stats, ag, prio)
25	    def norm():
26	        src = x[:].rearrange("p (a b) -> p a b", b=KD)
27	        if chunks < KD:
28	            src = src[:, :, bass.ds((k.core.on(nc.vector) % (KD // chunks)) * chunks, chunks)]
29	        stats.normalize(nc, xn[:], src)
30	    cost = 0.75 if chunks == KD else 0.07 + chunks * P / 2000.0
31	    return xn, op(f"norm{tag}", {"dve": (cost, norm)}, [ready], prio)
32	def plan_turn(k, tag, xn, normed, dst, gains, prio, ways):
33	    nc, op, out, chunks = k.nc, k.ops(f"ln1_{tag}"), {}, xn.shape[-1]
34	    per = min(8, chunks)
35	    for n, (bank, engine) in enumerate(ways):
36	        lo = n * per
37	        tile = Later(lambda bank=bank: k.acc(bank, (P, per, P), BF, name="ln1_t"))
38	        def pe(lo=lo, tile=tile):
39	            turn_chunks(nc, tile.open(), range(lo, lo + per), lambda d: [xn[:, :, d]], k.ident)
40	        def out_of(first, lo=lo, tile=tile, engine=engine):
41	            gain, bias = (lambda d, name=name: k.vec(name, d) for name in gains)
42	            return gain_out(nc, engine, tile, range(first, first + half), dst, gain, bias, lo)
43	        t = op(
44	            f"turn{tag}.{lo}", {"pe": (mm_us(P, per), pe)}, [normed, k.ready_ident], prio,
45	            opens=bank,
46	        )
47	        k.turned = t
~~~

Those lines answer: plan_turn opens its bank at the turn and closes it after the second half's evacuation, so warm_v could overlap in t; reference.py line 112 subtracts slope times the gap, with slopes down from 2 to the -0.25. The cond load waits on free, unseen. Which line passes free to plan_mods, before h_silu takes bank 5?

~~~text
$ grep -rnE 'plan_mods|ahead\(|free=|free =|bank\("condT"|bank\("b01ps"|bank\("turnh"' src
src/hunyuan/vectors.py:22:        ps.append(k.bank("b01ps", [128, 22], F32))
src/hunyuan/vectors.py:53:        ps.append(k.bank("turnh", [128, 32], BF))
src/hunyuan/mod.py:11:    k.cond_ps = k.bank("condT", [128, 2], F32)
src/hunyuan/ahead.py:24:def plan_mods(k, f, free):
src/hunyuan/ahead.py:52:def plan_ahead(k, f, loaded, gather_last, store_last):
src/whisper/frames.py:11:def load_ahead(k):
src/whisper/frames.py:19:def turn_ahead(k, f):
src/whisper/loads.py:13:    k.mem = {f: k.ahead(f"mem{f}", [128, D], BF) for f in range(AHEAD, NF)}
src/whisper/loads.py:15:    k.w_oO = k.ahead("w_oO", [128, NC, CW], BF)
src/whisper/loads.py:16:    k.w_oC = k.ahead("w_oC", [128, 2, CW], BF)
src/whisper/loads.py:37:        tile = k.ahead(name, [len(inputs), width], BF)
src/whisper/loads.py:40:    k.b_qkv = k.ahead("b_qkv", [1, 3 * CW], BF)
src/whisper/context.py:14:    def ahead(self, name, shape, dtype):
src/schedule.py:6:from src.hunyuan.ahead import plan_ahead, plan_mods, receive
src/schedule.py:15:    falcon.up_to_gelu(f, lambda free: plan_mods(h, f, free))
src/schedule.py:16:    def ahead(*args):
src/schedule.py:18:        return plan_ahead(h, *args, lambda: gather_last(f), lambda: falcon.store_last(f))
src/schedule.py:22:    hunyuan.to_x2(h, lambda: load_ahead(w))
src/schedule.py:23:    pieces = [lambda: turn_ahead(w, 0), lambda: [turn_ahead(w, f) for f in range(1, AHEAD)]]
src/falcon/plan.py:62:    plan_ahead(k, loaded)
~~~

The grep gave the call of plan_mods in src/schedule.py line 15, but which op free is was not shown, and bank 5 under condT stays open. The alignment of alibi and apart weighs most. By the terms of the diff, far keys at j of 4, 5 and 6 miss part of the distance. Does the check report wrong values, or does an open hazard come first?

## Verdict

1. The change scores each query block once, adds a distance table in place, then turns the exponentials. Before, added rows of ka held the key position, and those of qa the slope and the negated maximum, for the score matmuls. Now k.alibi is added to the scores after the matmuls, and k.apart shifts the far cut's minimum and bias.
2. Decisive risk: the table holds column minus 512, times minus slope. For block j, the near cut ends at column 640, so key 128j lies at column 512: correct. The far cut, keys 0 to 128(j-3), ends at column 512, so key c holds c - 128(j-3), whereas the true distance is c - 128j. The missing amount is always 384; apart[j-4] supplies 128(j-4): 0, 128, 256, 384. Only j=7 fits. For j=4, 5, 6, far logits are too high by 384, 256, 128 slopes. reference.py lines 36 and 112 subtract slope times gap, with slopes from 2 to the -0.25 downward. Minimum and bias share the error, so values stay finite.
3. SBUF closes by sizes: ka 153-157 KB, qa 157-161, alibi 161-171, p 171-179, pt 179-187, mix 187-188; kept begins at 189.
4. Slots: Planner.run frees s0 and s1 on closing. Ring order of p and pt under reordering is open, likely harmless.
5. warm_up takes t without opens, and normalize(1) holds t from its turn to its evacuation; warm_v between them is open.
6. Bank 5 is also Hunyuan's condT; free's op was not seen: open. d0 and d1 share banks 2 and 3 with s0 and s1; their ordering was not traced: open.
7. Wrong values weighs most.

Forecast: wrong values.

## The check

~~~text
tile_stack_falcon_hunyuan_whisper.py: 52 modules, 3603 lines
Relative error of output 0 in the simulator: 5.307e-02
Relative error of output 1 in the simulator: 5.929e-02
Relative error of output 2 in the simulator: 8.052e-03
E   AssertionError: relative error 5.307468e-02 > 2e-2 in output 0
E   assert 0.05307468480414982 < 0.02
1 failed
~~~

## Finding the cause

The check answered wrong values: relative error 5.307e-02 in output 0, 5.929e-02 in output 1. The forecast blamed the far cut's table columns at j of 4 to 6. Do the source lines of attention.py bind end and table for the far cut as the diff showed, and what shift does both add?

~~~text
$ cat -n src/falcon/attention.py | sed -n '12,72p'
12	    q, keys = block(j), (j + 1) * P
13	    op = lambda name, ways, deps, prio, **kw: k.op(f"{tag}.{name}", ways, deps, 10 + j + prio, scope=tag, **kw)
14	    cuts = [(max(0, keys - 512), keys)] + ([(0, keys - 512)] if keys > 512 else [])
15	    low = [k.next(f"low{n}", [P, HC], F32, 2) for n in range(len(cuts))]
16	    bias = [low[0]] + [k.next("bias", [P, HC], F32, 2) for _ in cuts[1:]]
17	    small = Later(lambda: k.acc("pv", (P, 512), F32, name="small"))
18	    def small_bf(lo):
19	        return small.tile[:, lo : lo + P].bitcast(BF).rearrange("p (a b) -> p a b", a=2)
20	    def weighted():
21	        return small.tile[:, P : P + HC * (DH + 1)].rearrange("p (h e) -> p h e", h=HC)
22	    first, pv_done = None, []
23	    for pair in range(2):
24	        heads, found, tiles = slice(2 * pair, 2 * pair + 2), [], []
25	        for n, (lo, hi) in enumerate(cuts):
26	            s, width = [Later(lambda e=e: k.acc(f"s{e}")) for e in range(2)], hi - lo
27	            def pe(pair=pair, lo=lo, hi=hi, s=s):
28	                for e in range(2):
29	                    rows = slice(64 * e, 64 * e + 64)
30	                    nc.tensor.matmul(
31	                        s[e].open()[:, : hi - lo], lhsT=k.qa[rows, pair, q], rhs=k.ka[rows, pair, lo:hi],
32	                        start=True, stop=True,
33	                    )
34	            ready = [k.q_done[j], *(k.k_done[b] for b in range(lo // P, hi // P)), *k.ready_alibi, k.scored]
35	            sc = k.scored = op(f"s{pair}.{lo}", {"pe": (mm_us(width), pe)}, ready, 0.5, opens=("s0", "s1"))
36	            tiles.append((sc, s))
37	            end = REACH if n == 0 else 512
38	            def least(e, n=n, pair=pair, s=s, table=slice(end - width, end)):
39	                h, at = 2 * pair + e, s[e][:, : table.stop - table.start]
40	                nc.vector.tensor_tensor_reduce(
41	                    at, at, k.alibi[:, h, table], scale=1.0, scalar=-MASKED, op0=ALU.add, op1=ALU.min,
42	                    accum_out=low[n][:, h : h + 1],
43	                )
44	            for e in range(2):
45	                dve = lambda e=e, least=least: least(e)
46	                found.append(op(f"low{2 * pair + e}.{lo}", {"dve": (0.1 + width / 960.0, dve)}, [sc], 0.1))
47	        if len(cuts) > 1:
48	            def both(heads=heads):
49	                far = k.apart[:, j - 4, heads]
50	                nc.vector.tensor_tensor(low[1][:, heads], low[1][:, heads], far, ALU.add)
51	                nc.vector.tensor_tensor(low[0][:, heads], low[0][:, heads], low[1][:, heads], ALU.min)
52	                nc.vector.tensor_tensor(bias[1][:, heads], low[0][:, heads], far, ALU.subtract)
53	            found = [op(f"both{pair}", {"dve": (0.2, both)}, found, 0.1)]
54	        for e in range(2):
55	            h, p = 2 * pair + e, Later(lambda: k.next("p", [P, NB * P], BF, 4))
56	            exps = []
57	            for n, (lo, hi) in enumerate(cuts):
58	                def act(n=n, lo=lo, hi=hi, e=e, h=h, p=p, s=tiles[n][1]):
59	                    nc.scalar.activation(p.opened()[:, lo:hi], s[e][:, : hi - lo], ACTF.Exp, bias=bias[n][:, h : h + 1], scale=-1.0)
60	                free = k.p_read[-4:-3]
61	                ready = found if len(cuts) > 1 else [found[e]]
62	                exps.append(op(f"exp{h}.{lo}", {"act": (act_us(hi - lo), act)}, [*ready, *free], 0.2, closes=[(tiles[n][0], f"s{e}")]))
63	            k.last_exp = exps[-1]
64	            t = Later(lambda: k.acc("t", (P, NB, P), BF, name="turned"))
65	            def turn_p(p=p, t=t):
66	                return turn(nc, [(t.opened()[:, b, :], p[:, block(b)]) for b in range(j + 1)], k.ident)
67	            a = op(f"turn{h}", {"pe": (mm_us(P, j + 1), turn_p)}, exps, 0.2, opens="t")
68	            k.p_read.append(a)
69	            pt = Later(lambda: k.next("pt", [P, NB, P], BF, 4))
70	            out = lambda engine, pt=pt, t=t: copy(nc, engine, pt.open()[:, : j + 1, :], t[:, : j + 1, :])
71	            ways = {
72	                "dve": (0.08 + dve_us(keys, 2), lambda out=out: out(DVE)), "act": (act_us(keys), lambda out=out: out(ACT)),
~~~

The far cut's distance is the suspect. Do the lines of constants.py confirm the iota base and length of alibi, the ramp's step and start, and the sign of minus_slope?

~~~text
$ cat -n src/falcon/constants.py | sed -n '56,101p'
56	    c = k.op("cols_" + names[0], {"dve": (0.2, lambda: copy(nc, DVE, out[:], turned[:]))}, [t], prio, closes=[t])
57	    for name in names:
58	        k.ready_vec[name] = c
59	def plan_scaled_vector(k, name, of, width, factor, prio):
60	    out = k.keep(name, [P, width])
61	    tile, at = k.vectors[of]
62	    emit = lambda: k.nc.vector.tensor_scalar(out[:], tile[:, at : at + width], factor, None, ALU.mult)
63	    k.vectors[name] = (out, 0)
64	    k.ready_vec[name] = k.op(name, {"dve": (0.1, emit)}, [k.ready_vec[of]], prio)
65	REACH = 640
66	def plan_scores(k):
67	    k.ka = k.at("ka", [P, 2, T], BF, "ka")
68	    k.qa = k.at("qa", [P, 2, T], BF, "qa")
69	    k.scored, k.p_read, k.pt_read = None, [], []
70	def plan_alibi(k, after):
71	    nc, op = k.nc, k.op
72	    slope, ramp = k.keep("slope", [P, HC], BF), k.keep("ramp", [P, 4])
73	    k.alibi = k.at("alibi", [P, HC, REACH], F32)
74	    k.apart = k.keep("apart", [P, 4, HC])
75	    minus = k.keep("minus_slope", [P, HC])
76	    def count():
77	        nc.gpsimd.iota(k.alibi[:, 0, :], pattern=[[1, REACH]], base=-512, channel_multiplier=0, allow_small_or_imprecise_dtypes=True)
78	        nc.gpsimd.iota(ramp[:], pattern=[[P, 4]], base=0, channel_multiplier=0, allow_small_or_imprecise_dtypes=True)
79	    def slopes():
80	        nc.vector.tensor_scalar(minus[:], slope[:], -1.0, None, ALU.mult)
81	    def scale(h):
82	        return lambda: nc.gpsimd.tensor_scalar(k.alibi[:, h, :], k.alibi[:, 0, :], minus[:, h : h + 1], None, ALU.mult)
83	    def mask():
84	        own = k.alibi[:, :, 512:]
85	        nc.gpsimd.affine_select(
86	            out=own, in_=own, compare_op=ALU.is_ge, fill=-MASKED, base=0, pattern=[[0, HC], [-1, P]], channel_multiplier=1
87	        )
88	    def far():
89	        for n in range(4):
90	            nc.vector.tensor_scalar(k.apart[:, n, :], slope[:], ramp[:, n : n + 1], None, ALU.mult)
91	    load = lambda: k.stream.plain(on_all_partitions(k, slope, ["slope"], HC), queue=nc.gpsimd)
92	    sl = op("slope", {"pool": (1.0, load)}, [k.ready_ident], prio=0.6, lag=3.0)
93	    c = op("alibi_count", {"pool": (1.4, count)}, [k.ready_ident, after], prio=2)
94	    m = op("minus_slope", {"dve": (0.1, slopes)}, [sl, after], prio=3)
95	    last = c
96	    for h in (3, 2, 1, 0):
97	        last = op(f"alibi{h}", {"pool": (1.1, scale(h))}, [m, last], prio=2)
98	    masked = op("alibi_mask", {"pool": (0.8, mask)}, [last], prio=2)
99	    k.ready_alibi = [masked, op("apart", {"dve": (0.3, far)}, [sl, c], prio=3)]
~~~

The check answered wrong values for outputs 0 and 1, with output 2 at 8.052e-03. Does reference.py define gap, the mask and the score scale as the kernel's table assumes?

~~~text
$ cat -n reference.py | sed -n '104,128p'
104	def _falcon(x, g_a, b_a, w_q, b_q, w_k, b_k, w_v, b_v, w_o, b_o, g_m, b_m, w_up, b_up, w_down, b_down, slope):
105	    x, g_a, b_a, w_q, b_q, w_k, b_k, w_v, b_v, w_o, b_o, g_m, b_m, w_up, b_up, w_down, b_down, slope = (a.astype(jnp.float32) for a in (x, g_a, b_a, w_q, b_q, w_k, b_k, w_v, b_v, w_o, b_o, g_m, b_m, w_up, b_up, w_down, b_down, slope))
106	    h = _ln(x, g_a, b_a, 1e-05)
107	    q = (h @ w_q + b_q).reshape(1024, 32, 1, 64)
108	    k = (h @ w_k + b_k).reshape(1024, 32, 64)
109	    val = (h @ w_v + b_v).reshape(1024, 32, 64)
110	    s = jnp.einsum("tkge,rke->kgtr", q, k) * 0.125
111	    gap = jnp.arange(1024)[:, None] - jnp.arange(1024)[None, :]
112	    s = s - slope.reshape(32, 1, 1, 1) * jnp.abs(gap).astype(jnp.float32)
113	    s = jnp.where((gap >= 0), s, -jnp.inf)
114	    mix = jnp.einsum("kgtr,rke->tkge", jax.nn.softmax(s, axis=-1), val).reshape(1024, 2048)
115	    y = mix @ w_o + b_o
116	    x = x + y
117	    h = _ln(x, g_m, b_m, 1e-05)
118	    pre = h @ w_up + b_up
119	    hid = jax.nn.gelu(pre, approximate=True)
120	    y = hid @ w_down + b_down
121	    x = x + y
122	    return x.astype(jnp.bfloat16)
123	
124	
125	def _hunyuan(x, mem, cond, w_mod, b_mod, w_q, b_q, w_k, b_k, w_v, b_v, g_qn, g_kn, w_o, b_o, w_cq, b_cq, w_ck, b_ck, w_cv, b_cv, g_cqn, g_ckn, w_co, b_co, w_up, b_up, w_down, b_down):
126	    x, mem, cond, w_mod, b_mod, w_q, b_q, w_k, b_k, w_v, b_v, g_qn, g_kn, w_o, b_o, w_cq, b_cq, w_ck, b_ck, w_cv, b_cv, g_cqn, g_ckn, w_co, b_co, w_up, b_up, w_down, b_down = (a.astype(jnp.float32) for a in (x, mem, cond, w_mod, b_mod, w_q, b_q, w_k, b_k, w_v, b_v, g_qn, g_kn, w_o, b_o, w_cq, b_cq, w_ck, b_ck, w_cv, b_cv, g_cqn, g_ckn, w_co, b_co, w_up, b_up, w_down, b_down))
127	    mod = (jax.nn.silu(cond) @ w_mod + b_mod).reshape(6, 1408)
128	    h = _ln(x, 1.0 + mod[1], mod[0], 1e-06)
~~~

The check answered wrong values for outputs 0 and 1; an error in the projection would also show there. Do the lines of evacuate.py multiply by the factor and then add the bias on both engines, as the negated queries and nb_q require?

~~~text
$ cat -n src/common/evacuate.py | sed -n '1,25p'
1	from src.common.base import ACTF, ALU
2	ACT, DVE = "act", "dve"
3	def copy(nc, engine, out, in_):
4	    return nc.scalar.copy(out=out, in_=in_) if engine == ACT else nc.vector.tensor_copy(out, in_)
5	def shift(nc, engine, out, in_, bias):
6	    if engine == ACT:
7	        return nc.scalar.activation(out, in_, ACTF.Identity, bias=bias)
8	    return nc.vector.tensor_scalar(out, in_, bias, None, ALU.add)
9	def scale_shift(nc, engine, out, in_, scale, bias):
10	    if engine == ACT:
11	        return nc.scalar.activation(out, in_, ACTF.Identity, bias=bias, scale=scale)
12	    return nc.vector.tensor_scalar(out, in_, scale, bias, ALU.mult, ALU.add)
13	def scale(nc, engine, out, in_, factor):
14	    if engine == ACT:
15	        return nc.scalar.activation(out, in_, ACTF.Copy, scale=factor)
16	    return nc.vector.tensor_scalar(out, in_, factor, None, ALU.mult)
17	def gelu(nc, out, in_, bias):
18	    return nc.scalar.activation(out, in_, ACTF.Gelu_apprx_tanh, bias=bias)
19	def spread(col, n):
20	    return col.unsqueeze(2).to_broadcast([col.shape[0], col.shape[1], n])
21	def hi_lo(nc, hi, lo, x):
22	    nc.vector.tensor_copy(hi, x)
23	    nc.vector.tensor_tensor(out=lo, in0=x, in1=hi, op=ALU.subtract)
24	class Drain:
25	    def __init__(self, tc):
~~~

Do the last lines of reference.py show that the Hunyuan layer takes the Falcon layer's output, so that one fault in attention explains both errors?

~~~text
$ cat -n reference.py | sed -n '183,190p'
183	def reference(falcon_x, falcon_g_a, falcon_b_a, falcon_w_q, falcon_b_q, falcon_w_k, falcon_b_k, falcon_w_v, falcon_b_v, falcon_w_o, falcon_b_o, falcon_g_m, falcon_b_m, falcon_w_up, falcon_b_up, falcon_w_down, falcon_b_down, falcon_slope, hunyuan_mem, hunyuan_cond, hunyuan_w_mod, hunyuan_b_mod, hunyuan_w_q, hunyuan_b_q, hunyuan_w_k, hunyuan_b_k, hunyuan_w_v, hunyuan_b_v, hunyuan_g_qn, hunyuan_g_kn, hunyuan_w_o, hunyuan_b_o, hunyuan_w_cq, hunyuan_b_cq, hunyuan_w_ck, hunyuan_b_ck, hunyuan_w_cv, hunyuan_b_cv, hunyuan_g_cqn, hunyuan_g_ckn, hunyuan_w_co, hunyuan_b_co, hunyuan_w_up, hunyuan_b_up, hunyuan_w_down, hunyuan_b_down, whisper_mem, whisper_g_a, whisper_b_a, whisper_w_q, whisper_b_q, whisper_w_k, whisper_b_k, whisper_w_v, whisper_b_v, whisper_w_o, whisper_b_o, whisper_g_c, whisper_b_c, whisper_w_cq, whisper_b_cq, whisper_w_ck, whisper_b_ck, whisper_w_cv, whisper_b_cv, whisper_w_co, 
184	    y0 = _falcon(falcon_x, falcon_g_a, falcon_b_a, falcon_w_q, falcon_b_q, falcon_w_k, falcon_b_k, falcon_w_v, falcon_b_v, falcon_w_o, falcon_b_o, falcon_g_m, falcon_b_m, falcon_w_up, falcon_b_up, falcon_w_down, falcon_b_down, falcon_slope)
185	    y1 = _hunyuan(y0[:768, :1408], hunyuan_mem, hunyuan_cond, hunyuan_w_mod, hunyuan_b_mod, hunyuan_w_q, hunyuan_b_q, hunyuan_w_k, hunyuan_b_k, hunyuan_w_v, hunyuan_b_v, hunyuan_g_qn, hunyuan_g_kn, hunyuan_w_o, hunyuan_b_o, hunyuan_w_cq, hunyuan_b_cq, hunyuan_w_ck, hunyuan_b_ck, hunyuan_w_cv, hunyuan_b_cv, hunyuan_g_cqn, hunyuan_g_ckn, hunyuan_w_co, hunyuan_b_co, hunyuan_w_up, hunyuan_b_up, hunyuan_w_down, hunyuan_b_down)
186	    y2 = _whisper(y1[:96, :1280], whisper_mem, whisper_g_a, whisper_b_a, whisper_w_q, whisper_b_q, whisper_w_k, whisper_b_k, whisper_w_v, whisper_b_v, whisper_w_o, whisper_b_o, whisper_g_c, whisper_b_c, whisper_w_cq, whisper_b_cq, whisper_w_ck, whisper_b_ck, whisper_w_cv, whisper_b_cv, whisper_w_co, whisper_b_co, whisper_g_m, whisper_b_m, whisper_w_up, whisper_b_up, whisper_w_down, whisper_b_down)
187	    return y0, y1, y2
~~~

The reference lines answer: the Hunyuan layer takes rows below 768 of y0, and the Whisper layer takes rows below 96 of y1; output 2 passing at 8.052e-03 fits a fault in later blocks. scale_shift multiplies, then adds. Does starting the far cut's table at column 0 bring all outputs below the limit?

The message names relative error 5.307e-02 in output 0 against the limit 2e-2. In src/falcon/attention.py, line 37 ends the far cut's table at column 512, so line 38 starts it at column 512 - width, with width = 128(j-3). In src/falcon/constants.py, line 77 gives column c the distance c - 512, so far key i gets i - 128(j-3). The true distance is i - 128j, which leaves 384 to be taken off. Lines 49, 50 and 52 of attention.py take off apart[j-4], by lines 78 and 90 of constants.py only 128(j-4) slopes: 0, 128, 256, 384. Blocks 4, 5 and 6 therefore favour far keys by 384, 256 and 128 slopes. Starting at column 0, key i gets i - 512, and 512 + 128(j-4) = 128j. Line 37, added by the change, set it off.

~~~diff
--- a/src/falcon/attention.py
+++ b/src/falcon/attention.py
@@ -34,7 +34,7 @@
             ready = [k.q_done[j], *(k.k_done[b] for b in range(lo // P, hi // P)), *k.ready_alibi, k.scored]
             sc = k.scored = op(f"s{pair}.{lo}", {"pe": (mm_us(width), pe)}, ready, 0.5, opens=("s0", "s1"))
             tiles.append((sc, s))
-            end = REACH if n == 0 else 512
+            end = REACH if n == 0 else width
             def least(e, n=n, pair=pair, s=s, table=slice(end - width, end)):
                 h, at = 2 * pair + e, s[e][:, : table.stop - table.start]
                 nc.vector.tensor_tensor_reduce(
~~~

The check likely passes. The far cut then reads columns 0 to width, which together with apart gives the true distance for blocks 4 to 7, so outputs 0 and 1 likely fall below 2e-2. The warm_up overlap in bank t stays unproven.

~~~text
tile_stack_falcon_hunyuan_whisper.py: 52 modules, 3603 lines
Relative error of output 0 in the simulator: 4.711e-03
Relative error of output 1 in the simulator: 5.466e-03
Relative error of output 2 in the simulator: 7.017e-03
1 passed
~~~

## Why

In src/falcon/attention.py line 37 ended the far cut's slice of k.alibi at column 512, so far key i was counted as i - 128(j-3) for query block j, while the near cut counted i - 128j. k.apart[:, j-4] from src/falcon/constants.py made up only 128(j-4) of the missing 384, so query blocks 4, 5 and 6 favoured far keys by 384, 256 and 128 slopes; block 7 was right. With that end alone changed to width, the slice starts at column 0: output 0's error fell from 5.307e-02 to 4.711e-03 and the check passed. The runs do not separate the three blocks. The outputs held where near and far keys of each query block were counted from one origin, and failed where some blocks had two.

Read before the verdict: src/common/planner.py:1-80, src/common/layout.py:1-80, src/common/arena.py:1-80, src/common/planner.py:80-130, src/falcon/ln1.py:46-125, src/hunyuan/ahead.py:20-99, src/falcon/ln1.py:10-47.
